# Will this change to a Trainium2 kernel pass its check?

The kernel runs 3 model parts in a row (vitl, musicgen, llama1b) on the 8 cores of one Trainium2 chip. It is written with Tile and Bass and kept as a source tree under src/, which a build step joins into one file. The check builds it, runs it in the instruction-level simulator with the race detector on, and compares the outputs with a reference. The source before the change passes.

## The change

~~~diff
--- a/src/common/consts.py
+++ b/src/common/consts.py
@@ -33,8 +33,10 @@
     for name in ("picks", "pick16", "odd", "own"):
         t = v.memset(c[name][:], 0.0)
     t.then_inc(s.dve, 1)
-    v.wait_ge(s.dve, n.dve + 2)
-    v.wait_ge(s.gp, n.gp + 2)
+    return n._replace(gp=n.gp + 3, dve=n.dve + 2)
+def build_picks(k, n):
+    nc, c, s = k.nc, k.sb, k.s
+    v = nc.vector
     with nc.allow_low_precision("sums of one 1 and zeros"):
         for i in range(NT):
             v.reduce_sum(c["picks"][:, i, J * i : J * i + J], c["ident"][:].rearrange("p (r j) -> p j r", j=J), axis=AX.X)
@@ -43,5 +45,5 @@
         src = c["ident"][:, 64 * h : 64 * h + 32].rearrange("p (i j o) -> p i j o", i=2, o=2)[:, :, :, 1]
         t = v.tensor_copy(c["odd"][:, h, :16].rearrange("p (i j) -> p i j", j=8), src)
     t.then_inc(s.dve, 1)
-    return n._replace(gp=n.gp + 3, dve=n.dve + 3)
+    return n._replace(dve=n.dve + 1)
 
--- a/src/common/mlp.py
+++ b/src/common/mlp.py
@@ -5,7 +5,7 @@
 DOWN = (7, 1, 2, 3, 4, 5)
 def up(k, n, w, first, parts, piece, leave):
     nc, sb, s = k.nc, k.sb, k.s
-    warm.idle(k, 14)
+    warm.idle(k, 8)
     nc.tensor.wait_ge(s.dve, n.dve)
     for a in range(2):
         slot = (piece + a) % AG_SLOTS
@@ -26,17 +26,24 @@
     nc, sb, s = k.nc, k.sb, k.s
     for load in range(first, first + parts):
         nc.tensor.wait_ge(s.load[load % RING], 16 * (load // RING + 1))
-    nc.tensor.wait_ge(*hidden)
     if tell:
         nc.gpsimd.wait_ge(s.pe, n.pe)
         exchange.tell(k, s.ag_free, release=[sb[f"ag{piece_in % AG_SLOTS}"][:], sb[f"ag{(piece_in + 1) % AG_SLOTS}"][:]])
         n = n._replace(tx=n.tx + 1)
+    def product(i, h, m):
+        return nc.tensor.matmul(k.ps[:, DOWN[2 * i + h], :], lhsT=sb["hid"][:, m, 128 * i : 128 * i + 128], rhs=sb[w][:, m, HALF * h : HALF * h + HALF], start=m == 0, stop=m == 3)
+    for h in range(2):
+        for m in range(3):
+            if h == 0:
+                nc.tensor.wait_ge(*hidden(m))
+            product(0, h, m)
+    nc.tensor.wait_ge(*hidden(3))
     for i in range(NT):
         for h in range(2):
+            for m in range(3 if i == 0 else 0, 4):
+                t = product(i, h, m)
+            t.then_inc(s.pe, 1)
             bank = k.ps[:, DOWN[2 * i + h], :]
-            for m in range(4):
-                t = nc.tensor.matmul(bank, lhsT=sb["hid"][:, m, 128 * i : 128 * i + 128], rhs=sb[w][:, m, HALF * h : HALF * h + HALF], start=m == 0, stop=m == 3)
-            t.then_inc(s.pe, 1)
             engine, copy, sem = (nc.vector, nc.vector.tensor_copy, s.dve) if h == 0 else (nc.scalar, nc.scalar.copy, s.act)
             engine.wait_ge(s.pe, n.pe + 2 * i + h + 1)
             copy(sb["part"][:, i, HALF * h : HALF * h + HALF], bank).then_inc(sem, 1)
@@ -47,7 +54,7 @@
             nc.gpsimd.wait_ge(s.rs_free, 16 * ((piece + i) // RS_SLOTS))
         exchange.scatter(k, sb[f"rs{slot}"][:], sb["part"][:, i, :], s.rs[slot], "R (S j) c -> S (R j) c")
     nc.tensor.wait_ge(s.dve, n.dve + 1)
-    warm.idle(k, 12)
+    warm.idle(k, 6)
     return n._replace(pe=n.pe + 6, act=n.act + 3, dve=n.dve + 3, tx=n.tx + 3)
 def collect(k, n, piece, tell):
     nc, sb, s = k.nc, k.sb, k.s
--- a/src/common/norm_rows.py
+++ b/src/common/norm_rows.py
@@ -29,7 +29,7 @@
     nc.gpsimd.tensor_tensor(mv[low, 3:4], mv[low, 2:3], sb["neghalf"][low, :], ALU.pow).then_inc(s.gp, 1)
     for a in range(2):
         nc.tensor.matmul(k.ps[:, 1 + a, 0:256], lhsT=shift, rhs=sb["sel8"][:, 2 * a : 2 * a + 2, :, :].rearrange("q k n l -> q (k n l)"), start=True, stop=False)
-    warm.idle(k, 9)
+    warm.idle(k, 6)
     nc.tensor.wait_ge(s.dve, n.dve + 7)
     for a in range(2):
         for b in range(2):
--- a/src/common/qkv.py
+++ b/src/common/qkv.py
@@ -1,6 +1,6 @@
 from src.common.sems import RING
 from src.common.shapes import ACT, ALU, KT, T, natural
-def run(k, n, w, first, rhs, order, when, bias=None):
+def run(k, n, w, first, rhs, order, when, banks, bias=None):
     nc, sb, s = k.nc, k.sb, k.s
     for j, name in enumerate(w):
         nc.tensor.wait_ge(s.load[(first + j) % RING], 16 * ((first + j) // RING + 1))
@@ -8,7 +8,7 @@
             if j == 0:
                 for sem, value in when.get(kk, ()):
                     nc.tensor.wait_ge(sem, value)
-            src, acc = rhs(kk), k.ps[:, 4 + j, :T]
+            src, acc = rhs(kk), k.ps[:, banks[j], :T]
             if len(src.shape) > 2:
                 acc = natural(acc)
             t = nc.tensor.matmul(acc, lhsT=sb[name][:, kk, :], rhs=src, start=a == 0, stop=a == KT - 1)
@@ -23,10 +23,10 @@
     nc.scalar.wait_ge(s.pe, n.pe + 1)
     for h in range(2):
         H = slice(64 * h, 64 * h + 64)
-        leave("act", sb["q2"][H, h, :], k.ps[H, 4, :T], 0, H).then_inc(s.act, 1)
+        leave("act", sb["q2"][H, h, :], k.ps[H, banks[0], :T], 0, H).then_inc(s.act, 1)
     nc.vector.wait_ge(s.pe, n.pe + 2)
-    leave("dve", sb["kT"][:], k.ps[:, 5, :T], 1, slice(0, 128)).then_inc(s.dve, 1)
+    leave("dve", sb["kT"][:], k.ps[:, banks[1], :T], 1, slice(0, 128)).then_inc(s.dve, 1)
     nc.scalar.wait_ge(s.pe, n.pe + 3)
-    leave("act", sb["vT"][:], k.ps[:, 6, :T], 2, slice(0, 128)).then_inc(s.act, 1)
+    leave("act", sb["vT"][:], k.ps[:, banks[2], :T], 2, slice(0, 128)).then_inc(s.act, 1)
     return n._replace(pe=n.pe + 3, act=n.act + 3, dve=n.dve + 1)
 
--- a/src/llama1b/config.py
+++ b/src/llama1b/config.py
@@ -1,5 +1,5 @@
 EPS = 1e-6
-GATE, UP, DOWN = 28, 32, 36
+GATE, UP, DOWN = 36, 44, 52
 VEC = 4
 SLOTS, OUT = 128, 96
 CHUNKS = 4
--- a/src/llama1b/down.py
+++ b/src/llama1b/down.py
@@ -9,7 +9,7 @@
     slot = lambda c: sb[f"rs{cfg.REDUCE + c // 2}"][:, HALF * (c % 2) : HALF * (c % 2) + HALF]
     for c in range(cfg.CHUNKS):
         nc.tensor.matmul(k.ps[32 * c : 32 * c + 32, 0, :], lhsT=sb["odd"][:, c % 2, :], rhs=sb["y1"][:], start=True, stop=False)
-    for load in range(cfg.DOWN, cfg.DOWN + 4):
+    for load in range(cfg.DOWN, cfg.DOWN + 8):
         nc.tensor.wait_ge(s.load[load % RING], 16 * (load // RING + 1))
     nc.tensor.wait_ge(s.dve, n.dve)
     for c in range(cfg.CHUNKS):
--- a/src/llama1b/gate_up.py
+++ b/src/llama1b/gate_up.py
@@ -9,27 +9,25 @@
         engine.wait_ge(s.dve, n.dve)
         engine.tensor_tensor(sb[f"lh{half}"][:], sb["lhall"][:], g, ALU.mult).then_inc(sem, 1)
     slots = lambda t: t.rearrange("p r (i j) -> p i r j", i=2)
-    for m in range(8):
-        for up in range(2):
-            acc = k.ps[:, 3 + 2 * (m % 2) + up, 0:128]
-            if m == 0:
-                for load in range(cfg.UP if up else cfg.GATE, (cfg.UP if up else cfg.GATE) + 4):
+    acc = lambda up, m: k.ps[:, 3 + 2 * up + m % 2, 128 * (m // 2) : 128 * (m // 2) + 128]
+    for up, (w, first) in enumerate((("l_wgate", cfg.GATE), ("l_wup", cfg.UP))):
+        for m in range(8):
+            if m >= 2:
+                nc.tensor.wait_ge(*((s.dve, n.dve + m) if up else (s.act, n.act + m - 1)))
+            for kk in range(16):
+                if m == 0 and kk % 2 == 0:
+                    load = first + kk // 2
                     nc.tensor.wait_ge(s.load[load % RING], 16 * (load // RING + 1))
-            if m >= 2 and not up:
-                nc.tensor.wait_ge(s.dve, n.dve + m)
-            for kk in range(16):
                 if m == 0 and not up and kk % 8 == 0:
                     nc.tensor.wait_ge(*((s.gp, n.gp + 1) if kk else (s.dve, n.dve + 1)))
-                t = nc.tensor.matmul(acc.rearrange("p (i r j) -> p i r j", i=2, r=8), lhsT=sb["l_wup" if up else "l_wgate"][:, kk, 128 * m : 128 * m + 128],
+                t = nc.tensor.matmul(acc(up, m).rearrange("p (i r j) -> p i r j", i=2, r=8), lhsT=sb[w][:, kk, 128 * m : 128 * m + 128],
                                      rhs=slots(sb[f"lh{kk // 8}"][:, :, kk % 8, :]), start=kk == 0, stop=kk == 15)
             t.then_inc(s.pe, 1)
-        gate, up_acc = (k.ps[:, 3 + 2 * (m % 2) + up, 0:128] for up in range(2))
-        nc.scalar.wait_ge(s.pe, n.pe + 2 * m + 1)
-        if m >= 2:
-            nc.scalar.wait_ge(s.dve, n.dve + m)
-        nc.scalar.activation(sb["sl"][:, m % 2, :], gate, ACT.Silu).then_inc(s.act, 1)
-        nc.vector.wait_ge(s.pe, n.pe + 2 * m + 2)
+    for m in range(8):
+        nc.scalar.wait_ge(s.pe, n.pe + m + 1)
+        nc.scalar.activation(sb["sl"][:, m, :], acc(0, m), ACT.Silu).then_inc(s.act, 1)
+        nc.vector.wait_ge(s.pe, n.pe + 8 + m + 1)
         nc.vector.wait_ge(s.act, n.act + m + 1)
-        nc.vector.tensor_tensor(sb["hidT"][:, m, :], up_acc, sb["sl"][:, m % 2, :], ALU.mult).then_inc(s.dve, 1)
+        nc.vector.tensor_tensor(sb["hidT"][:, m, :], acc(1, m), sb["sl"][:, m, :], ALU.mult).then_inc(s.dve, 1)
     return n._replace(pe=n.pe + 16, act=n.act + 8, dve=n.dve + 9, gp=n.gp + 1)
 
--- a/src/llama1b/norm.py
+++ b/src/llama1b/norm.py
@@ -30,7 +30,7 @@
     v.tensor_copy(mv[up, 3:4], mv[low, 3:4]).then_inc(s.dve, 1)
     v.wait_ge(s.dve, n.dve + 6)
     v.tensor_scalar(sb["scale"][:, 0:32].rearrange("p (h t) -> p h t", h=2), sb["odd"][:, :, :16], mv[:, 3:4], None, ALU.mult).then_inc(s.dve, 1)
-    warm.idle(k, 10)
+    warm.idle(k, 6)
     nc.tensor.wait_ge(s.dve, n.dve + 7)
     for q in range(4):
         t = nc.tensor.matmul(k.ps[:, 1, 32 * q : 32 * q + 32], lhsT=y1[:, 128 * q : 128 * q + 128], rhs=sb["scale"][:, 0:32], start=True, stop=True)
--- a/src/llama1b/plan.py
+++ b/src/llama1b/plan.py
@@ -7,14 +7,14 @@
     "l_wgate": ([128, 16, 1024], BF, 0), "l_wup": ([128, 16, 1024], BF, 32 * KB), "l_wdn": ([128, 8, 2048], BF, 64 * KB)}
 FRONT, FRONT_END = arena.stack(plan.LAYERS, [
     ("lh", [128, KT, 16], BF), ("lhall", [128, CORES, KT, 16], BF), ("lh0", [128, CORES, KT, 16], BF), ("lh1", [128, CORES, KT, 16], BF),
-    ("sl", [128, 2, 128], BF), ("hidT", [128, 8, 128], BF), ("fin", [128, HALF], BF)])
+    ("sl", [128, 8, 128], BF), ("hidT", [128, 8, 128], BF), ("fin", [128, HALF], BF)])
 BACK, BACK_END = arena.stack(plan.TABLE["q2"][2], [("lpart", [128, 2048], BF), *((f"y2_{c}", [128, HALF], BF) for c in range(cfg.CHUNKS))])
 assert BACK_END <= plan.TABLE["rec"][2]
 GAIN, END = arena.stack(plan.LAYERS + 21 * KB, [("gv", [16, 128], BF), ("gcol", [128, 16], FP)])
 TABLE = WEIGHTS | FRONT | BACK | GAIN
 def loads(k):
     rows = ((cfg.GATE, "l_wgate", "gate"), (cfg.UP, "l_wup", "up"), (cfg.DOWN, "l_wdn", "down"))
-    return [x for at, name, c in rows for x in parts(at, k.sb[name][:], tiles(k.io["llama1b_w_" + c]), 4)]
+    return [x for at, name, c in rows for x in parts(at, k.sb[name][:], tiles(k.io["llama1b_w_" + c]), 8)]
 def vectors(k):
     return [(k.sb["gv"][:], k.io["llama1b_g_m"].rearrange("(k p) -> k p", p=128))]
 
--- a/src/musicgen/attention.py
+++ b/src/musicgen/attention.py
@@ -4,8 +4,8 @@
 from src.musicgen import config as cfg
 def run(k, n):
     s, sb = k.s, k.sb
-    warm.idle(k, 14)
-    n = qkv.run(k, n, ("m_wq", "m_wk", "m_wv"), cfg.WQ, lambda kk: tile(k, cfg.GATHER_IN, kk), PIECE_TILES[0] + PIECE_TILES[1], arrivals(k, cfg.GATHER_IN))
+    warm.idle(k, 8)
+    n = qkv.run(k, n, ("m_wq", "m_wk", "m_wv"), cfg.WQ, lambda kk: tile(k, cfg.GATHER_IN, kk), PIECE_TILES[0] + PIECE_TILES[1], arrivals(k, cfg.GATHER_IN), (4, 5, 6))
     n = attend.run(k, n, causal=True)
     k.nc.gpsimd.wait_ge(s.dve, n.dve)
     exchange.scatter(k, sb["mixall1"][:, :384].rearrange("p (r l) -> p r l", r=8), sb["mixT"][:], s.mix[1], "R p S t -> S p R t")
--- a/src/musicgen/config.py
+++ b/src/musicgen/config.py
@@ -1,7 +1,7 @@
 EPS = 1e-5
 MK = 6
-MEM, WCK, WCV = 8, 9, 10
-WQ, WO, WCQ, WCO, WUP, WDN = 15, 18, 20, 22, 24, 26
+MEM, WCK, WCV = 10, 11, 12
+WQ, WO, WCQ, WCO, WUP, WDN = 17, 20, 24, 28, 32, 34
 VEC = 3
 GATHER_IN, GATHER_MLP, REDUCE = 2, 4, 3
 
--- a/src/musicgen/cross.py
+++ b/src/musicgen/cross.py
@@ -7,7 +7,7 @@
     nc, sb, s = k.nc, k.sb, k.s
     nc.tensor.wait_ge(s.act, n.act - 1)
     nc.tensor.wait_ge(s.dve, n.dve - 1)
-    for load in (cfg.WCQ, cfg.WCQ + 1):
+    for load in range(cfg.WCQ, cfg.WCQ + 4):
         nc.tensor.wait_ge(s.load[load % RING], 16 * (load // RING + 1))
     for r in range(CORES):
         for a, kk in enumerate(ORDER):
--- a/src/musicgen/mlp.py
+++ b/src/musicgen/mlp.py
@@ -8,7 +8,7 @@
         nc.scalar.wait_ge(s.pe, n.pe + m + 1)
         nc.scalar.activation(sb["hid"][:, m, :], k.ps[:, 3 + m, :T], ACT.Gelu_apprx_tanh).then_inc(s.act, 1)
     n = mlp.up(k, n, "m_wup", cfg.WUP, 2, cfg.GATHER_MLP, leave)._replace(act=n.act + 4)
-    n = mlp.down(k, n, "m_wdn", cfg.WDN, 2, cfg.REDUCE, (s.act, n.act), piece_in=cfg.GATHER_MLP, tell=False)
+    n = mlp.down(k, n, "m_wdn", cfg.WDN, 2, cfg.REDUCE, lambda m: (s.act, n.act - 3 + m), piece_in=cfg.GATHER_MLP, tell=False)
     nc.scalar.preload_act_table(ACT.Silu)
     return n
 
--- a/src/musicgen/plan.py
+++ b/src/musicgen/plan.py
@@ -22,9 +22,9 @@
             Load(cfg.WCK, sb["m_wck"][:], tiles(io["musicgen_w_ck"])), Load(cfg.WCV, sb["m_wcv"][:], tiles(io["musicgen_w_cv"]))]
 def loads(k):
     sb, io = k.sb, k.io
-    two = lambda at, c: parts(at, sb["m_w" + c][:], tiles(io["musicgen_w_" + {"up": "up", "dn": "down"}.get(c, c)]), 2)
+    some = lambda at, c, count: parts(at, sb["m_w" + c][:], tiles(io["musicgen_w_" + {"dn": "down"}.get(c, c)]), count)
     out = [Load(cfg.WQ + j, sb["m_w" + c][:], tiles(io["musicgen_w_" + c])) for j, c in enumerate("qkv")]
-    return out + two(cfg.WO, "o") + two(cfg.WCQ, "cq") + two(cfg.WCO, "co") + two(cfg.WUP, "up") + two(cfg.WDN, "dn")
+    return out + some(cfg.WO, "o", 4) + some(cfg.WCQ, "cq", 4) + some(cfg.WCO, "co", 4) + some(cfg.WUP, "up", 2) + some(cfg.WDN, "dn", 2)
 def vectors(k):
     io, sb, out = k.io, k.sb, []
     for i, c in enumerate("acm"):
--- a/src/musicgen/project.py
+++ b/src/musicgen/project.py
@@ -4,7 +4,7 @@
     nc, s, sb = k.nc, k.s, k.sb
     rows.residual(k, ["y0"])
     nc.tensor.wait_ge(s.mix[1], 16)
-    n = rows.project(k, n, "mixall1", "m_wo", cfg.WO, 2)
+    n = rows.project(k, n, "mixall1", "m_wo", cfg.WO, 4)
     src = k.ps[:, rows.BANK, :]
     n = norm_rows.run(k, n, src, (s.pe, n.pe), cfg.EPS, sb["gain2"][:], sb["shift2"][:], sb["mine0"])
     nc.scalar.wait_ge(s.dve, n.dve - 3)
--- a/src/musicgen/project_cross.py
+++ b/src/musicgen/project_cross.py
@@ -5,7 +5,7 @@
     nc, s, sb = k.nc, k.s, k.sb
     rows.residual(k, ["hi", "lo"])
     nc.tensor.wait_ge(s.dve, n.dve)
-    n = rows.project(k, n, "cmix", "m_wco", cfg.WCO, 2)
+    n = rows.project(k, n, "cmix", "m_wco", cfg.WCO, 4)
     src = k.ps[:, rows.BANK, :]
     n = norm_rows.run(k, n, src, (s.pe, n.pe), cfg.EPS, sb["gain3"][:], sb["shift3"][:], sb["mine1"])
     n = send(k, n, "mine1", cfg.GATHER_MLP)
--- a/src/schedule.py
+++ b/src/schedule.py
@@ -17,28 +17,28 @@
     nc, s = k.nc, k.s
     with section(k, "vitl", s.done[0]):
         nc.scalar.preload_act_table_set(EXP_LN)
-        stream.issue(k, w[0:8])
+        stream.issue(k, w[0:10])
         stream.vectors(k, nc.scalar, v_cfg.VEC_IN, v_plan.vectors_in(k))
         n = consts.build(k, n)
         nc.scalar.wait_ge(s.dve, 2)
         stream.vectors(k, nc.scalar, v_cfg.VEC_OWN, own_rows(k))
         stream.vectors(k, nc.scalar, v_cfg.VEC_MID, v_plan.vectors_mid(k))
         nc.tensor.wait_ge(s.dve, 1)
-        warm.idle(k, 24)
+        warm.idle(k, 16)
         n = v_norm.run(k, n)
         nc.gpsimd.wait_ge(s.pe, n.pe)
         exchange.tell(k, s.entered, release=[k.sb["x"][:], k.sb["xn"][:]])
         n = n._replace(tx=1)
-        stream.issue(k, w[8:15], after=[(s.pe, n.pe)])
+        stream.issue(k, w[10:20], after=[(s.pe, n.pe)])
         n = v_attention.run(k, n)
         n = m_source.run(k, n)
-        warm.idle(k, 8)
-        stream.issue(k, w[15:19], after=[(s.mix[0], 16)])
+        warm.idle(k, 4)
+        stream.issue(k, w[20:22], after=[(s.mix[0], 16)])
         stream.vectors(k, nc.sync, m_cfg.VEC, m_plan.vectors(k))
         n = v_project.run(k, n)
-        stream.issue(k, w[19:21], after=[(s.ag[1], 16)])
+        stream.issue(k, w[22:25], after=[(s.ag[1], 16)])
         n = v_mlp.run(k, n)
-        stream.issue(k, w[21:22], after=[(s.rs[2], 16)])
+        stream.issue(k, w[25:26], after=[(s.rs[2], 16)])
         n = v_out.run(k, n)
         close(k, n)
     return n
@@ -46,20 +46,21 @@
     nc, s = k.nc, k.s
     with section(k, "musicgen", s.done[1], [(s.stored[0], "y0all")]):
         n = m_norm.run(k, n)
+        nc.gpsimd.wait_ge(s.ag[3], 16)
         n = outputs.send(k, n, "y0", "y0all", s.rows[0])
-        stream.issue(k, w[22:28], after=[(s.ag[3], 16)])
+        stream.issue(k, w[26:32], after=[(s.ag[3], 16)])
         n = m_attention.run(k, n)
-        warm.idle(k, 10)
+        warm.idle(k, 5)
         nc.gpsimd.wait_ge(s.rows[0], 96)
         nc.gpsimd.nop().then_inc(s.stored[0], 1)
-        stream.issue(k, w[28:33], after=[(s.mix[1], 16)])
+        stream.issue(k, w[32:44], after=[(s.mix[1], 16)])
         n = m_project.run(k, n)
         n = m_cross.queries(k, n)
         n = m_cross.run(k, n)
         n = m_project_cross.run(k, n)
-        stream.issue(k, w[33:35], after=[(s.ag[1], 32)])
+        stream.issue(k, w[44:48], after=[(s.ag[1], 32)])
         n = m_mlp.run(k, n)
-        stream.issue(k, w[35:36], after=[(s.rs[1], 32)])
+        stream.issue(k, w[48:49], after=[(s.rs[1], 32)])
         stream.vectors(k, nc.sync, l_cfg.VEC, l_plan.vectors(k))
         n = m_out.run(k, n)
         close(k, n)
@@ -70,9 +71,10 @@
     with section(k, "llama1b", s.done[2], [(s.stored[1], "y1all")] + [(s.stored[2 + c], f"y2_{c}") for c in chunks]):
         n = l_norm.run(k, n)
         n = l_norm.gain(k, n)
+        nc.gpsimd.wait_ge(s.lh, 16)
         n = outputs.send(k, n, "y1", "y1all", s.rows[1])
-        stream.issue(k, w[36:40], after=[(s.lh, 16)])
-        warm.idle(k, 12)
+        stream.issue(k, w[49:60], after=[(s.lh, 16)])
+        warm.idle(k, 6)
         n = l_gate_up.run(k, n)
         nc.gpsimd.wait_ge(s.rows[1], 96)
         nc.gpsimd.nop().then_inc(s.stored[1], 1)
--- a/src/vitl/attention.py
+++ b/src/vitl/attention.py
@@ -1,10 +1,12 @@
-from src.common import attend, exchange, qkv
+from src.common import attend, consts, exchange, qkv
 from src.common.shapes import ALU, KT
 from src.vitl import config as cfg
+from src.vitl.norm_in import LEAVE, count
 def run(k, n):
     s, sb = k.s, k.sb
-    when = {kk: [(s.act, n.act - 3 + kk // 2)] if kk % 2 == 0 else [(s.dve, n.dve - 3 + kk // 2)] for kk in range(KT)}
-    n = qkv.run(k, n, ("v_wq", "v_wk", "v_wv"), cfg.WQ, lambda kk: sb["hT"][:, kk, :], range(KT), when, bias=sb["vcol"][:, 16:19])
+    when = {kk: [(s.act, n.act - 3 + count(kk, 0)) if e == 0 else (s.dve, n.dve - 5 + count(kk, 1))] for kk, e in enumerate(LEAVE)}
+    n = qkv.run(k, n, ("v_wq", "v_wk", "v_wv"), cfg.WQ, lambda kk: sb["hT"][:, kk, :], range(KT), when, (0, 1, 2), bias=sb["vcol"][:, 16:19])
+    n = consts.build_picks(k, n)
     n = attend.run(k, n, causal=False)
     k.nc.gpsimd.wait_ge(s.dve, n.dve)
     k.nc.gpsimd.wait_ge(s.entered, 16)
--- a/src/vitl/config.py
+++ b/src/vitl/config.py
@@ -1,5 +1,5 @@
 EPS = 1e-5
-X, WQ, WO, WUP, WDN = 0, 3, 6, 11, 13
+X, WQ, WO, WUP, WDN = 0, 3, 6, 13, 15
 VEC_IN, VEC_OWN, VEC_MID = 0, 1, 2
 SIGMOID = 1.702
 
--- a/src/vitl/mlp.py
+++ b/src/vitl/mlp.py
@@ -14,7 +14,7 @@
         nc.vector.wait_ge(s.act, n.act + m + 1)
         nc.vector.scalar_tensor_tensor(hid[:, m, :], bank, vcol[:, 19 + m : 20 + m], sig[:, m % 2, :], ALU.add, ALU.mult).then_inc(s.dve, 1)
     n = mlp.up(k, n, "v_wup", cfg.WUP, 2, 0, leave)._replace(act=n.act + 4, dve=n.dve + 4)
-    n = mlp.down(k, n, "v_wdn", cfg.WDN, 2, 0, (s.dve, n.dve), piece_in=0, tell=True)
+    n = mlp.down(k, n, "v_wdn", cfg.WDN, 2, 0, lambda m: (s.dve, n.dve - 3 + m), piece_in=0, tell=True)
     nc.scalar.preload_act_table_set("natural_log_exp_and_others")
     return n
 
--- a/src/vitl/norm_in.py
+++ b/src/vitl/norm_in.py
@@ -1,44 +1,51 @@
-from src.common.shapes import ACT, ALU, KT, NT, narrow
+from src.common.shapes import ACT, ALU, D, KT, NT
 from src.vitl import config as cfg
-NORMED = (8, 12, 13)
-def turned(k, kk):
-    bank, at = kk % 2 + 2 * (kk // 4), 384 * (kk // 2 % 2)
-    return narrow(k, bank)[:, at : at + 384]
+LEAVE = (0, 1, 1, 0, 1, 1, 0, 1)
+def count(k, engine):
+    return sum(e == engine for e in LEAVE[: k + 1])
 def run(k, n):
     nc, sb, s = k.nc, k.sb, k.s
     x, xn, st, mv, vcol = (sb[c] for c in ("x", "xn", "st_in", "mv_in", "vcol"))
     ident = sb["ident"]
-    def norm(i):
-        nc.vector.wait_ge(s.gp, n.gp + i + 1)
-        nc.vector.tensor_scalar(xn[:, i, :], x[:, i, :], mv[:, i, 0:1], mv[:, i, 3:4], ALU.subtract, ALU.mult).then_inc(s.dve, 1)
-    for i in range(NT):
-        nc.vector.wait_ge(s.load[cfg.X + i], 16)
-        nc.vector.bn_stats(st[:, i, 0:6], x[:, i, 0:512])
-        nc.vector.bn_stats(st[:, i, 6:12], x[:, i, 512:1024]).then_inc(s.dve, 1)
-        nc.vector.wait_ge(s.dve, n.dve + 4 * i + 1)
-        nc.vector.bn_aggr(mv[:, i, 0:2], st[:, i, :]).then_inc(s.dve, 1)
-        nc.vector.wait_ge(s.dve, n.dve + 4 * i + 2)
-        nc.vector.tensor_scalar(mv[:, i, 2:3], mv[:, i, 1:2], cfg.EPS, None, ALU.add).then_inc(s.dve, 1)
-        nc.gpsimd.wait_ge(s.dve, n.dve + 4 * i + 3)
-        nc.gpsimd.tensor_tensor(mv[:, i, 3:4], mv[:, i, 2:3], sb["neghalf"][:], ALU.pow).then_inc(s.gp, 1)
-        if i == 0:
-            nc.vector.wait_ge(s.pe, n.pe + 1)
-            nc.vector.tensor_copy(vcol[:, 0:23], narrow(k, 4)[:, 0:23]).then_inc(s.dve, 1)
-        else:
-            norm(i - 1)
-    norm(NT - 1)
+    v, a, g = nc.vector, nc.scalar, nc.gpsimd
+    a.wait_ge(s.load[cfg.X + 2], 16)
+    a.activation(xn[:, 2, :], x[:, 2, :], ACT.Identity, scale=-1.0 / D, accum_out=mv[:, 2, 0:1]).then_inc(s.act, 1)
+    a.wait_ge(s.act, n.act + 1)
+    a.activation(xn[:, 2, :], x[:, 2, :], ACT.Square, bias=mv[:, 2, 0:1], accum_out=mv[:, 2, 1:2]).then_inc(s.act, 1)
+    g.wait_ge(s.act, n.act + 2)
+    g.tensor_scalar(mv[:, 2, 2:3], mv[:, 2, 1:2], 1.0 / D, cfg.EPS, ALU.mult, ALU.add).then_inc(s.gp, 1)
+    g.wait_ge(s.gp, n.gp + 1)
+    g.tensor_tensor(mv[:, 2, 3:4], mv[:, 2, 2:3], sb["neghalf"][:], ALU.pow).then_inc(s.gp, 1)
+    for i in range(2):
+        v.wait_ge(s.load[cfg.X + i], 16)
+        v.bn_stats(st[:, i, 0:6], x[:, i, 0:512])
+        v.bn_stats(st[:, i, 6:12], x[:, i, 512:1024]).then_inc(s.dve, 1)
+        v.wait_ge(s.dve, n.dve + 2 * i + 1)
+        v.bn_aggr(mv[:, i, 0:2], st[:, i, :]).then_inc(s.dve, 1)
+        g.wait_ge(s.dve, n.dve + 2 * i + 2)
+        g.tensor_scalar(mv[:, i, 2:3], mv[:, i, 1:2], cfg.EPS, None, ALU.add).then_inc(s.gp, 1)
+        g.wait_ge(s.gp, n.gp + 2 * i + 3)
+        g.tensor_tensor(mv[:, i, 3:4], mv[:, i, 2:3], sb["neghalf"][:], ALU.pow).then_inc(s.gp, 1)
+    for at, i, op in ((2, 2, ALU.add), (4, 0, ALU.subtract), (6, 1, ALU.subtract)):
+        v.wait_ge(s.gp, n.gp + at)
+        v.tensor_scalar(xn[:, i, :], x[:, i, :], mv[:, i, 0:1], mv[:, i, 3:4], op, ALU.mult).then_inc(s.dve, 1)
+    v.wait_ge(s.pe, n.pe + 1)
+    v.tensor_copy(vcol[:, 0:23], k.ps[:, 7, 384:407]).then_inc(s.dve, 1)
     nc.tensor.wait_ge(s.gp, n.gp - 1)
     nc.tensor.wait_ge(s.vec[cfg.VEC_IN], 16 * 6)
-    nc.tensor.transpose(narrow(k, 4)[:, 0:23], sb["vp"][:], ident[:23, :23]).then_inc(s.pe, 1)
-    for i in range(NT):
-        nc.tensor.wait_ge(s.dve, n.dve + NORMED[i])
+    nc.tensor.matmul(k.ps[:, 7, 384:407], lhsT=sb["vp"][:], rhs=ident[:23, :23], start=True, stop=True).then_inc(s.pe, 1)
+    for a_, i in enumerate((2, 0, 1)):
+        nc.tensor.wait_ge(s.dve, n.dve + 5 + a_ + (i == 1))
         for kk in range(KT):
-            t = nc.tensor.transpose(turned(k, kk)[:, 128 * i : 128 * i + 128], xn[:, i, 128 * kk : 128 * kk + 128], ident[:])
+            t = nc.tensor.matmul(k.ps[:, kk, 128 * i : 128 * i + 128], lhsT=xn[:, i, 128 * kk : 128 * kk + 128], rhs=ident[:], start=True, stop=True)
         t.then_inc(s.pe, 1)
-    nc.scalar.wait_ge(s.pe, n.pe + 4)
-    nc.vector.wait_ge(s.pe, n.pe + 4)
-    for kk in range(0, KT, 2):
-        nc.scalar.activation(sb["hT"][:, kk, :], turned(k, kk), ACT.Identity, bias=vcol[:, 8 + kk : 9 + kk], scale=vcol[:, kk : kk + 1]).then_inc(s.act, 1)
-        nc.vector.tensor_scalar(sb["hT"][:, kk + 1, :], turned(k, kk + 1), vcol[:, kk + 1 : kk + 2], vcol[:, 9 + kk : 10 + kk], ALU.mult, ALU.add).then_inc(s.dve, 1)
-    return n._replace(pe=n.pe + 4, act=n.act + 4, dve=n.dve + 17, gp=n.gp + 3)
+    a.wait_ge(s.pe, n.pe + 4)
+    v.wait_ge(s.pe, n.pe + 4)
+    for kk, engine in enumerate(LEAVE):
+        gain, bias, src = vcol[:, kk : kk + 1], vcol[:, 8 + kk : 9 + kk], k.ps[:, kk, 0:384]
+        if engine == 0:
+            a.activation(sb["hT"][:, kk, :], src, ACT.Identity, bias=bias, scale=gain).then_inc(s.act, 1)
+        else:
+            v.tensor_scalar(sb["hT"][:, kk, :], src, gain, bias, ALU.mult, ALU.add).then_inc(s.dve, 1)
+    return n._replace(pe=n.pe + 4, act=n.act + 5, dve=n.dve + 13, gp=n.gp + 6)
 
--- a/src/vitl/plan.py
+++ b/src/vitl/plan.py
@@ -19,7 +19,7 @@
     sb, io = k.sb, k.io
     out = [Load(cfg.X + i, sb["x"][:, i, :], io["vitl_x"][128 * i : 128 * i + 128, :]) for i in range(NT)]
     out += [Load(cfg.WQ + j, sb["v_w" + c][:], tiles(io["vitl_w_" + c])) for j, c in enumerate("qkv")]
-    return out + parts(cfg.WO, sb["v_wo"][:], tiles(io["vitl_w_o"]), 2)
+    return out + parts(cfg.WO, sb["v_wo"][:], tiles(io["vitl_w_o"]), 4)
 def loads_mlp(k):
     sb, io = k.sb, k.io
     return parts(cfg.WUP, sb["v_wup"][:], tiles(io["vitl_w_up"]), 2) + parts(cfg.WDN, sb["v_wdn"][:], tiles(io["vitl_w_down"]), 2)
--- a/src/vitl/project.py
+++ b/src/vitl/project.py
@@ -7,7 +7,7 @@
     nc.tensor.wait_ge(s.vec[cfg.VEC_MID], 16 * 5)
     rows.residual(k, ["own"], "v_bo")
     nc.tensor.wait_ge(s.mix[0], 16)
-    n = rows.project(k, n, "mixall0", "v_wo", cfg.WO, 2)
+    n = rows.project(k, n, "mixall0", "v_wo", cfg.WO, 4)
     src = k.ps[:, rows.BANK, :]
     n = norm_rows.run(k, n, src, (s.pe, n.pe), cfg.EPS, sb["gain0"][:], sb["shift0"][:], sb["mine0"])
     n = send(k, n, "mine0", 0)
~~~

## Review

The change renumbers the weight loads behind v_wo (which still starts at load 6), moves build_picks into vitl attention, and gives the QKV products of vitl banks 0, 1 and 2. The first question is how the whole run is ordered: what does src/schedule.py place before and after each issue of loads, and on which waits do those issues stand?

~~~text
$ cat -n src/schedule.py | sed -n '1,80p'
1	from concourse import bass
2	from src.common import consts, exchange, outputs, stream, warm
3	from src.common.section import close, section
4	from src.common.shapes import HALF, J, NT
5	from src.llama1b import config as l_cfg, down as l_down, gate_up as l_gate_up, norm as l_norm, plan as l_plan
6	from src.musicgen import attention as m_attention, config as m_cfg, cross as m_cross, mlp as m_mlp, norm_in as m_norm
7	from src.musicgen import out as m_out, plan as m_plan, project as m_project, project_cross as m_project_cross, source as m_source
8	from src.vitl import attention as v_attention, config as v_cfg, mlp as v_mlp, norm_in as v_norm, out as v_out, plan as v_plan, project as v_project
9	EXP_LN = "natural_log_exp_and_others"
10	def own_rows(k):
11	    pid = k.nc.scalar.partition_id()
12	    x, own = k.io["vitl_x"], k.sb["own"]
13	    return [(own[64 * h + J * i : 64 * h + J * i + J, :], x[bass.ds(pid * J + 128 * i, J), HALF * h : HALF * h + HALF]) for i in range(NT) for h in range(2)]
14	def loads(k):
15	    return stream.check(v_plan.loads_front(k) + m_plan.loads_source(k) + v_plan.loads_mlp(k) + m_plan.loads(k) + l_plan.loads(k))
16	def vitl(k, n, w):
17	    nc, s = k.nc, k.s
18	    with section(k, "vitl", s.done[0]):
19	        nc.scalar.preload_act_table_set(EXP_LN)
20	        stream.issue(k, w[0:8])
21	        stream.vectors(k, nc.scalar, v_cfg.VEC_IN, v_plan.vectors_in(k))
22	        n = consts.build(k, n)
23	        nc.scalar.wait_ge(s.dve, 2)
24	        stream.vectors(k, nc.scalar, v_cfg.VEC_OWN, own_rows(k))
25	        stream.vectors(k, nc.scalar, v_cfg.VEC_MID, v_plan.vectors_mid(k))
26	        nc.tensor.wait_ge(s.dve, 1)
27	        warm.idle(k, 24)
28	        n = v_norm.run(k, n)
29	        nc.gpsimd.wait_ge(s.pe, n.pe)
30	        exchange.tell(k, s.entered, release=[k.sb["x"][:], k.sb["xn"][:]])
31	        n = n._replace(tx=1)
32	        stream.issue(k, w[8:15], after=[(s.pe, n.pe)])
33	        n = v_attention.run(k, n)
34	        n = m_source.run(k, n)
35	        warm.idle(k, 8)
36	        stream.issue(k, w[15:19], after=[(s.mix[0], 16)])
37	        stream.vectors(k, nc.sync, m_cfg.VEC, m_plan.vectors(k))
38	        n = v_project.run(k, n)
39	        stream.issue(k, w[19:21], after=[(s.ag[1], 16)])
40	        n = v_mlp.run(k, n)
41	        stream.issue(k, w[21:22], after=[(s.rs[2], 16)])
42	        n = v_out.run(k, n)
43	        close(k, n)
44	    return n
45	def musicgen(k, n, w):
46	    nc, s = k.nc, k.s
47	    with section(k, "musicgen", s.done[1], [(s.stored[0], "y0all")]):
48	        n = m_norm.run(k, n)
49	        n = outputs.send(k, n, "y0", "y0all", s.rows[0])
50	        stream.issue(k, w[22:28], after=[(s.ag[3], 16)])
51	        n = m_attention.run(k, n)
52	        warm.idle(k, 10)
53	        nc.gpsimd.wait_ge(s.rows[0], 96)
54	        nc.gpsimd.nop().then_inc(s.stored[0], 1)
55	        stream.issue(k, w[28:33], after=[(s.mix[1], 16)])
56	        n = m_project.run(k, n)
57	        n = m_cross.queries(k, n)
58	        n = m_cross.run(k, n)
59	        n = m_project_cross.run(k, n)
60	        stream.issue(k, w[33:35], after=[(s.ag[1], 32)])
61	        n = m_mlp.run(k, n)
62	        stream.issue(k, w[35:36], after=[(s.rs[1], 32)])
63	        stream.vectors(k, nc.sync, l_cfg.VEC, l_plan.vectors(k))
64	        n = m_out.run(k, n)
65	        close(k, n)
66	    return n
67	def llama1b(k, n, w):
68	    nc, s = k.nc, k.s
69	    chunks = range(l_cfg.CHUNKS)
70	    with section(k, "llama1b", s.done[2], [(s.stored[1], "y1all")] + [(s.stored[2 + c], f"y2_{c}") for c in chunks]):
71	        n = l_norm.run(k, n)
72	        n = l_norm.gain(k, n)
73	        n = outputs.send(k, n, "y1", "y1all", s.rows[1])
74	        stream.issue(k, w[36:40], after=[(s.lh, 16)])
75	        warm.idle(k, 12)
76	        n = l_gate_up.run(k, n)
77	        nc.gpsimd.wait_ge(s.rows[1], 96)
78	        nc.gpsimd.nop().then_inc(s.stored[1], 1)
79	        n = l_down.run(k, n)
80	        for c in chunks:
~~~

The lines showed that the issues after the first follow fixed waits (pe, mix, ag, rs, lh), and that m_wq to m_wv, by the diff now loads 17 to 19, move to the issue after v_norm. What do stream.issue and stream.check do with order, queue and ring semaphore?

~~~text
$ grep -rnE . src/common/stream.py
1:from typing import Any, NamedTuple
2:from src.common.sems import RING
3:class Load(NamedTuple):
4:    n: int
5:    dst: Any
6:    src: Any
7:def check(loads):
8:    assert [x.n for x in loads] == list(range(len(loads)))
9:    return loads
10:def issue(k, loads, after=()):
11:    for sem, value in after:
12:        k.nc.sync.wait_ge(sem, value)
13:    for n, dst, src in loads:
14:        if n >= RING:
15:            k.nc.sync.wait_ge(k.s.load[n % RING], 16 * (n // RING))
16:        k.nc.sync.dma_start(out=dst, in_=src).then_inc(k.s.load[n % RING], 16)
17:def vectors(k, engine, batch, pairs):
18:    for dst, src in pairs:
19:        engine.dma_start(out=dst, in_=src).then_inc(k.s.vec[batch], 16)
20:def tiles(w):
21:    return w.rearrange("(k p) m -> p k m", p=128)
22:def parts(first, dst, src, count):
23:    step = dst.shape[1] // count
24:    return [Load(first + a, dst[:, step * a : step * a + step, :], src[:, step * a : step * a + step, :]) for a in range(count)]
~~~

stream.py showed that load n waits for load n minus RING on sync and increments s.load[n % RING]; consumers do not figure in that wait. Next, memory: which offsets do the tables give the tiles?

~~~text
$ grep -rnE 'KB|stack\(|TABLE|assert|\[128, |\[\d+, |RING|_SLOTS|END|LAYERS' src
src/main.py:18:    sb = arena.place_all(consts.TABLE, plan.TABLE, v_plan.TABLE, m_plan.TABLE, l_plan.TABLE)
src/vitl/plan.py:2:from src.common.arena import BF, FP, KB
src/vitl/plan.py:3:from src.common.plan import LAYERS
src/vitl/plan.py:8:    "v_wq": ([128, KT, 128], BF, 0), "v_wk": ([128, KT, 128], BF, 2 * KB), "v_wv": ([128, KT, 128], BF, 4 * KB),
src/vitl/plan.py:9:    "v_wo": ([128, KT, D], BF, 6 * KB), "v_wup": ([128, KT, 512], BF, 22 * KB), "v_wdn": ([128, 4, D], BF, 30 * KB),
src/vitl/plan.py:11:X_AT, XN_AT, HT_AT = LAYERS, LAYERS + 6 * KB, LAYERS + 12 * KB
src/vitl/plan.py:12:OTHERS, END = arena.stack(LAYERS + 18 * KB, [
src/vitl/plan.py:13:    ("own", [128, HALF], BF), ("vp", [23, 128], BF), ("vcol", [128, 24], FP), ("bup_s", [128, 4], FP),
src/vitl/plan.py:14:    ("st_in", [128, NT, 12], FP), ("mv_in", [128, NT, 4], FP),
src/vitl/plan.py:16:TABLE = WEIGHTS | OTHERS | {
src/vitl/plan.py:17:    "x": ([128, NT, D], BF, X_AT), "xn": ([128, NT, D], BF, XN_AT), "hT": ([128, KT, T], BF, HT_AT)}
src/musicgen/cross.py:2:from src.common.sems import RING
src/musicgen/cross.py:11:        nc.tensor.wait_ge(s.load[load % RING], 16 * (load // RING + 1))
src/musicgen/source.py:2:from src.common.sems import RING
src/musicgen/source.py:8:        nc.tensor.wait_ge(s.load[load % RING], 16 * (load // RING + 1))
src/musicgen/plan.py:2:from src.common.arena import BF, KB
src/musicgen/plan.py:3:from src.common.plan import LAYERS
src/musicgen/plan.py:8:    "m_wck": ([128, cfg.MK, 128], BF, 38 * KB), "m_wcv": ([128, cfg.MK, 128], BF, 38 * KB + 1536),
src/musicgen/plan.py:9:    "m_wq": ([128, KT, 128], BF, 41 * KB), "m_wk": ([128, KT, 128], BF, 43 * KB), "m_wv": ([128, KT, 128], BF, 45 * KB),
src/musicgen/plan.py:10:    "m_wo": ([128, KT, D], BF, 47 * KB), "m_wcq": ([128, KT, D], BF, 63 * KB), "m_wco": ([128, KT, D], BF, 79 * KB),
src/musicgen/plan.py:11:    "m_wup": ([128, KT, 512], BF, 96 * KB), "m_wdn": ([128, 4, D], BF, 104 * KB),
src/musicgen/plan.py:13:OTHERS, END = arena.stack(LAYERS, [
src/musicgen/plan.py:14:    ("mem", [128, 128 * cfg.MK], BF), ("memT", [128, cfg.MK, 128], BF), ("kvmine", [128, 2, 128], BF),
src/musicgen/plan.py:15:    ("kv", [128, CORES, 2, 128], BF), ("cq", [128, CORES, 2, 64], BF), ("cp", [128, CORES, 2, OWN], BF),
src/musicgen/plan.py:16:    ("ctop", [128, CORES], BF), ("ctopT", [CORES, 2, 64], BF), ("crec", [128, CORES, OWN], arena.FP),
src/musicgen/plan.py:17:    ("cmix", [128, CORES * OWN + 16], BF), ("y1all", [128, NT, D], BF)])
src/musicgen/plan.py:18:TABLE = WEIGHTS | OTHERS
src/common/arena.py:2:KB = 1024
src/common/arena.py:3:WEIGHTS = 112 * KB
src/common/arena.py:5:STATE = CONSTS + 8 * KB
src/common/arena.py:6:END = 206 * KB
src/common/arena.py:11:        nc.alloc_sbuf_tensor("arena", [128, END + 32], U8)
src/common/arena.py:12:        self.psum = nc.alloc_psum_tensor("banks", [128, BANKS, 512], F32)
src/common/arena.py:17:        assert offset % 32 == 0 and offset + size <= END, (name, offset, size)
src/common/arena.py:28:def stack(start, rows):
src/common/stream.py:2:from src.common.sems import RING
src/common/stream.py:8:    assert [x.n for x in loads] == list(range(len(loads)))
src/common/stream.py:14:        if n >= RING:
src/common/stream.py:15:            k.nc.sync.wait_ge(k.s.load[n % RING], 16 * (n // RING))
src/common/stream.py:16:        k.nc.sync.dma_start(out=dst, in_=src).then_inc(k.s.load[n % RING], 16)
(103 lines in all)
~~~

Tables: m_wq to m_wv occupy 41 to 47 KB of the weights; cut at 40, the list missed common/plan.py, so neighbours stay open. Hazards: banks 0 to 2 reused while q, k or v leaves; picks and odd built late; down starting before hidden(3); bank 7 shared in v_norm; larger sl; gpsimd blocked at ag[3]. Which banks does attend write first, after which waits?

~~~text
$ cat -n src/common/attend.py | sed -n '1,80p'
1	from src.common.shapes import ACT, ALU, AX, NT, T, by_token, narrow, natural
2	KEYED = ((6, 0, 1), (2, 3, 4))
3	SCALE = 0.125
4	def run(k, n, causal):
5	    nc, sb, s = k.nc, k.sb, k.s
6	    q2, kT, p, v, top, topT = (sb[c] for c in ("q2", "kT", "p", "v", "top", "topT"))
7	    lo = lambda b: 128 * b if causal else 0
8	    def scores(h, i):
9	        w = 128 * (i + 1) if causal else T
10	        bank = k.ps[:, 3 * h + i, :]
11	        t = nc.tensor.matmul(bank[:, :w], lhsT=q2[:, h, 128 * i : 128 * i + 128], rhs=kT[:, :w], start=True, stop=not causal)
12	        if causal:
13	            t = nc.tensor.matmul(bank[:, 128 * i : w], lhsT=sb["ident"][:], rhs=sb["mask_qk"][:], start=False, stop=True)
14	        t.then_inc(s.pe, 1)
15	    def keyed(h, b):
16	        bank = k.ps[:, KEYED[h][b], :]
17	        nc.tensor.matmul(bank[:, lo(b) : T], lhsT=kT[:, 128 * b : 128 * b + 128], rhs=q2[:, h, lo(b) :], start=True, stop=False)
18	        if causal:
19	            nc.tensor.matmul(bank[:, lo(b) : lo(b) + 128], lhsT=sb["ident"][:], rhs=sb["mask_kq"][:], start=False, stop=False)
20	    def fold(h, b):
21	        bank = k.ps[:, KEYED[h][b], :]
22	        for i in range(lo(b) // 128, NT):
23	            t = nc.tensor.matmul(bank[:, 128 * i : 128 * i + 128], lhsT=sb["minus3"][:, i, :], rhs=topT[:, h, :], start=False, stop=i == NT - 1)
24	        t.then_inc(s.pe, 1)
25	    def turn_top(h):
26	        nc.tensor.transpose(narrow(k, 7)[0:3, 512 + 128 * h : 640 + 128 * h], top[:, h, 0:3], sb["ident"][:]).then_inc(s.pe, 1)
27	    def weigh(h):
28	        H = slice(64 * h, 64 * h + 64)
29	        for b in range(NT):
30	            nc.tensor.wait_ge(s.act, n.act + 2 + 3 * h + b)
31	            nc.tensor.matmul(k.ps[H, 5, lo(b) : T], lhsT=v[:, b, H], rhs=p[:, h, b, lo(b) :], start=b == 0, stop=b == NT - 1)
32	            t = nc.tensor.matmul(k.ps[H, 6, lo(b) : T], lhsT=sb["ones"][:], rhs=p[:, h, b, lo(b) :], start=b == 0, stop=b == NT - 1)
33	        return t
34	    nc.tensor.wait_ge(s.act, n.act - 1)
35	    nc.tensor.wait_ge(s.dve, n.dve)
36	    for h in range(2):
37	        for i in range(NT):
38	            scores(h, i)
39	    nc.tensor.wait_ge(s.act, n.act)
40	    for i in range(NT):
41	        t = nc.tensor.transpose(narrow(k, 7)[:, 128 * i : 128 * i + 128], sb["vT"][:, 128 * i : 128 * i + 128], sb["ident"][:])
42	    t.then_inc(s.pe, 1)
43	    for b in range(NT):
44	        if b:
45	            nc.tensor.wait_ge(s.dve, n.dve + b)
46	        keyed(0, b)
47	    nc.tensor.wait_ge(s.dve, n.dve + 3)
48	    nc.tensor.wait_ge(s.act, n.act + 1)
49	    turn_top(0)
50	    keyed(1, 0)
51	    nc.tensor.wait_ge(s.dve, n.dve + 5)
52	    for b in range(NT):
53	        fold(0, b)
54	    keyed(1, 1)
55	    nc.tensor.wait_ge(s.dve, n.dve + 6)
56	    keyed(1, 2)
57	    nc.tensor.wait_ge(s.dve, n.dve + 7)
58	    turn_top(1)
59	    nc.tensor.wait_ge(s.dve, n.dve + 8)
60	    for b in range(NT):
61	        fold(1, b)
62	    weigh(0)
63	    weigh(1).then_inc(s.pe, 1)
64	    def maxima(h, i):
65	        w = 128 * (i + 1) if causal else T
66	        nc.vector.wait_ge(s.pe, n.pe + 3 * h + i + 1)
67	        nc.vector.reduce_max(top[:, h, i : i + 1], k.ps[:, 3 * h + i, :w], axis=AX.X).then_inc(s.dve, 1)
68	    def topT_out(h):
69	        nc.vector.wait_ge(s.pe, n.pe + 8 + 4 * h)
70	        nc.vector.tensor_copy(topT[:, h, :], narrow(k, 7)[0:3, 512 + 128 * h : 640 + 128 * h]).then_inc(s.dve, 1)
71	    for i in range(NT):
72	        maxima(0, i)
73	    maxima(1, 0)
74	    topT_out(0)
75	    maxima(1, 1)
76	    maxima(1, 2)
77	    topT_out(1)
78	    nc.vector.wait_ge(s.act, n.act + 9)
79	    nc.vector.tensor_tensor(by_token(sb["mixT"][:]), natural(k.ps[:, 5, :T]), natural(sb["rec"][:]), ALU.mult).then_inc(s.dve, 1)
80	    nc.scalar.wait_ge(s.pe, n.pe + 7)
~~~

attend, lines 34 to 39: the PE waits for s.act n.act-1 and s.dve n.dve, writes scores into banks 0 to 5, then waits for n.act. With v in bank 2, scores(0, 2) may meet an unread v. Which increments count, and what lies between the products and leaves in src/common/qkv.py?

~~~text
$ cat -n src/common/qkv.py | sed -n '1,40p'
1	from src.common.sems import RING
2	from src.common.shapes import ACT, ALU, KT, T, natural
3	def run(k, n, w, first, rhs, order, when, bias=None):
4	    nc, sb, s = k.nc, k.sb, k.s
5	    for j, name in enumerate(w):
6	        nc.tensor.wait_ge(s.load[(first + j) % RING], 16 * ((first + j) // RING + 1))
7	        for a, kk in enumerate(order):
8	            if j == 0:
9	                for sem, value in when.get(kk, ()):
10	                    nc.tensor.wait_ge(sem, value)
11	            src, acc = rhs(kk), k.ps[:, 4 + j, :T]
12	            if len(src.shape) > 2:
13	                acc = natural(acc)
14	            t = nc.tensor.matmul(acc, lhsT=sb[name][:, kk, :], rhs=src, start=a == 0, stop=a == KT - 1)
15	        t.then_inc(s.pe, 1)
16	    def leave(engine, dst, src, j, rows):
17	        if bias is None:
18	            return nc.scalar.copy(dst, src) if engine == "act" else nc.vector.tensor_copy(dst, src)
19	        b = bias[rows, j : j + 1]
20	        if engine == "act":
21	            return nc.scalar.activation(dst, src, ACT.Identity, bias=b)
22	        return nc.vector.tensor_scalar(dst, src, b, None, ALU.add)
23	    nc.scalar.wait_ge(s.pe, n.pe + 1)
24	    for h in range(2):
25	        H = slice(64 * h, 64 * h + 64)
26	        leave("act", sb["q2"][H, h, :], k.ps[H, 4, :T], 0, H).then_inc(s.act, 1)
27	    nc.vector.wait_ge(s.pe, n.pe + 2)
28	    leave("dve", sb["kT"][:], k.ps[:, 5, :T], 1, slice(0, 128)).then_inc(s.dve, 1)
29	    nc.scalar.wait_ge(s.pe, n.pe + 3)
30	    leave("act", sb["vT"][:], k.ps[:, 6, :T], 2, slice(0, 128)).then_inc(s.act, 1)
31	    return n._replace(pe=n.pe + 3, act=n.act + 3, dve=n.dve + 1)
~~~

The same lines of attend left open whether the s.dve wait carries the read of v, since build_picks now adds the last of those increments. Does a line of src/common/consts.py, among those that become build_picks, wait on the scalar engine?

~~~text
$ cat -n src/common/consts.py | sed -n '1,50p'
1	from src.common import arena
2	from src.common.arena import BF, FP
3	from src.common.shapes import ALU, AX, J, NT
4	NEG = -(2.0 ** 100)
5	TABLE, _END = arena.stack(arena.CONSTS, [
6	    ("ident", [128, 128], BF), ("mask_qk", [128, 128], BF), ("mask_kq", [128, 128], BF), ("ones", [128, 64], BF),
7	    ("picks", [128, NT, 64], BF), ("half2", [2, 2, 64], BF), ("sel8", [8, 4, 2, 64], BF), ("minus3", [3, 3, 128], BF),
8	    ("minus8", [8, 8, 128], BF), ("pick16", [128, 32], BF), ("odd", [128, 2, 32], BF), ("neghalf", [128, 1], FP), ("zeros", [128, 512], BF)])
9	assert _END <= arena.STATE
10	def diagonal(nc, t, pattern, value):
11	    nc.gpsimd.affine_select(t, t, pattern, ALU.not_equal, value, base=0, channel_multiplier=1)
12	def build(k, n):
13	    nc, c, s = k.nc, k.sb, k.s
14	    g = nc.gpsimd
15	    g.memset(c["ident"][:], 0.0)
16	    for name in ("half2", "minus3", "mask_qk", "mask_kq", "sel8", "minus8", "q2"):
17	        g.memset(c[name][:], 0.0)
18	    g.memset(c["neghalf"][:], -0.5).then_inc(s.gp, 1)
19	    g.wait_ge(s.gp, n.gp + 1)
20	    g.affine_select(c["ident"][:], c["ident"][:], [[-1, 128]], ALU.not_equal, 1.0, base=0, channel_multiplier=1).then_inc(s.gp, 1)
21	    diagonal(nc, c["minus3"][:], [[-1, 3], [0, 128]], -1.0)
22	    diagonal(nc, c["half2"][:], [[-1, 2], [0, 64]], 1.0)
23	    diagonal(nc, c["minus8"][:], [[-1, 8], [0, 128]], -1.0)
24	    diagonal(nc, c["sel8"][:], [[-1, 4], [-4, 2], [0, 64]], 1.0)
25	    for q, name in ((1, "mask_qk"), (-1, "mask_kq")):
26	        t = g.affine_select(c[name][:], c[name][:], [[-q, 128]], ALU.is_ge, NEG, base=0, channel_multiplier=q)
27	    t.then_inc(s.gp, 1)
28	    v = nc.vector
29	    v.memset(c["zeros"][:], 0.0).then_inc(s.dve, 1)
30	    v.memset(c["ones"][:], 1.0)
31	    for name in ("mixall0", "mixall1"):
32	        v.memset(c[name][:, 384:], 0.0)
33	    for name in ("picks", "pick16", "odd", "own"):
34	        t = v.memset(c[name][:], 0.0)
35	    t.then_inc(s.dve, 1)
36	    v.wait_ge(s.dve, n.dve + 2)
37	    v.wait_ge(s.gp, n.gp + 2)
38	    with nc.allow_low_precision("sums of one 1 and zeros"):
39	        for i in range(NT):
40	            v.reduce_sum(c["picks"][:, i, J * i : J * i + J], c["ident"][:].rearrange("p (r j) -> p j r", j=J), axis=AX.X)
41	        v.reduce_sum(c["pick16"][:, :16].rearrange("p (i j) -> p i j", j=8), c["ident"][:].rearrange("p (i r j) -> p i j r", i=2, j=8), axis=AX.X)
42	    for h in range(2):
43	        src = c["ident"][:, 64 * h : 64 * h + 32].rearrange("p (i j o) -> p i j o", i=2, o=2)[:, :, :, 1]
44	        t = v.tensor_copy(c["odd"][:, h, :16].rearrange("p (i j) -> p i j", j=8), src)
45	    t.then_inc(s.dve, 1)
46	    return n._replace(gp=n.gp + 3, dve=n.dve + 3)
~~~

qkv line 30: v leaves on the scalar engine after s.pe n.pe+3 alone; consts lines 38 to 45 hold no scalar wait, so no wait read so far orders scores(0, 2) after that leave. An earlier fault could still come first: where do lib/concourse files report races?

~~~text
$ grep -rnE 'race_detect|RaceDetect|race detector|[Dd]ata race|vector clock|happens.before' lib/concourse
(library or docs, not printed)
~~~

The attend hazard stands on lines read; banks held by other code are still open. Which lines of src/common write or read PSUM through k.ps, or use the BANK, picks, odd and accum_out names?

~~~text
$ grep -rnE 'k\.ps\[|BANK =|def idle|def narrow|accum_out|"picks"|"odd"' src/common
src/common/warm.py:1:BANK = 7
src/common/warm.py:2:def idle(k, products, bank=BANK):
src/common/warm.py:5:        k.nc.tensor.matmul(k.ps[:, bank, :], lhsT=z[:, 0:128], rhs=z[:], start=True, stop=True)
src/common/section.py:11:        listed[(done, 5)] = [k.sb[t][:] for t in sorted(k.sb.used - {t for _, t in stored})] + [k.ps[:]]
src/common/norm_rows.py:31:        nc.tensor.matmul(k.ps[:, 1 + a, 0:256], lhsT=shift, rhs=sb["sel8"][:, 2 * a : 2 * a + 2, :, :].rearrange("q k n l -> q (k n l)"), start=True, stop=False)
src/common/norm_rows.py:37:            t = nc.tensor.matmul(k.ps[:, 1 + a, 128 * b : 128 * b + 128], lhsT=hg[:, at : at + 128], rhs=scale[:], start=False, stop=b == 1)
src/common/norm_rows.py:41:                k.ps[:, 1 + a, 0:256].rearrange("p (b n l) -> p b n l", b=2, n=2)[:, :, :, :OWN])
src/common/mlp.py:18:                t = nc.tensor.matmul(natural(k.ps[:, 3 + m, :T]), lhsT=sb[w][:, kk, 128 * m : 128 * m + 128],
src/common/mlp.py:36:            bank = k.ps[:, DOWN[2 * i + h], :]
src/common/mlp.py:58:            t = nc.tensor.matmul(k.ps[64 * h : 64 * h + 64, 0, :], lhsT=sb["picks"][:, i, :], rhs=sb[f"rs{slot}"][:, HALF * h : HALF * h + HALF], start=False, stop=i == NT - 1)
src/common/rows.py:3:BANK = 0
src/common/rows.py:7:        nc.tensor.matmul(k.ps[:, BANK, :], lhsT=sb["ident"][:], rhs=sb[t][:], start=a == 0, stop=False)
src/common/rows.py:9:        nc.tensor.matmul(k.ps[:, BANK, :], lhsT=sb["half2"][:].rearrange("q n l -> q (n l)"), rhs=sb[bias][:], start=False, stop=False)
src/common/rows.py:17:            t = nc.tensor.matmul(k.ps[half(h), BANK, :], lhsT=sb[src][:, OWN * kk : OWN * kk + 64],
src/common/consts.py:7:    ("picks", [128, NT, 64], BF), ("half2", [2, 2, 64], BF), ("sel8", [8, 4, 2, 64], BF), ("minus3", [3, 3, 128], BF),
src/common/consts.py:8:    ("minus8", [8, 8, 128], BF), ("pick16", [128, 32], BF), ("odd", [128, 2, 32], BF), ("neghalf", [128, 1], FP), ("zeros", [128, 512], BF)])
src/common/consts.py:33:    for name in ("picks", "pick16", "odd", "own"):
src/common/consts.py:40:            v.reduce_sum(c["picks"][:, i, J * i : J * i + J], c["ident"][:].rearrange("p (r j) -> p j r", j=J), axis=AX.X)
src/common/consts.py:44:        t = v.tensor_copy(c["odd"][:, h, :16].rearrange("p (i j) -> p i j", j=8), src)
src/common/attend.py:10:        bank = k.ps[:, 3 * h + i, :]
src/common/attend.py:16:        bank = k.ps[:, KEYED[h][b], :]
src/common/attend.py:21:        bank = k.ps[:, KEYED[h][b], :]
src/common/attend.py:31:            nc.tensor.matmul(k.ps[H, 5, lo(b) : T], lhsT=v[:, b, H], rhs=p[:, h, b, lo(b) :], start=b == 0, stop=b == NT - 1)
src/common/attend.py:32:            t = nc.tensor.matmul(k.ps[H, 6, lo(b) : T], lhsT=sb["ones"][:], rhs=p[:, h, b, lo(b) :], start=b == 0, stop=b == NT - 1)
src/common/attend.py:67:        nc.vector.reduce_max(top[:, h, i : i + 1], k.ps[:, 3 * h + i, :w], axis=AX.X).then_inc(s.dve, 1)
src/common/attend.py:79:    nc.vector.tensor_tensor(by_token(sb["mixT"][:]), natural(k.ps[:, 5, :T]), natural(sb["rec"][:]), ALU.mult).then_inc(s.dve, 1)
src/common/attend.py:85:            nc.scalar.activation(p[:, h, b, lo(b) :], k.ps[:, KEYED[h][b], lo(b) : T], ACT.Exp, scale=SCALE).then_inc(s.act, 1)
src/common/attend.py:87:    nc.scalar.activation(sb["rec"][:], k.ps[:, 6, :T], ACT.Ln).then_inc(s.act, 1)
src/common/shapes.py:33:def narrow(k, bank):
src/common/shapes.py:34:    return k.ps[:, bank, :].bitcast(BF16)
src/common/qkv.py:11:            src, acc = rhs(kk), k.ps[:, 4 + j, :T]
src/common/qkv.py:26:        leave("act", sb["q2"][H, h, :], k.ps[H, 4, :T], 0, H).then_inc(s.act, 1)
src/common/qkv.py:28:    leave("dve", sb["kT"][:], k.ps[:, 5, :T], 1, slice(0, 128)).then_inc(s.dve, 1)
src/common/qkv.py:30:    leave("act", sb["vT"][:], k.ps[:, 6, :T], 2, slice(0, 128)).then_inc(s.act, 1)
~~~

The lib list pointed to race_detector.pyi; the src list gave warm BANK 7, rows BANK 0, norm_rows banks 1 and 2, and attend 0 to 6. Is a race judged on ordering edges or only on times, per lines 1 to 75 of race_detector.pyi?

~~~text
$ cat -n lib/concourse/race_detector.pyi | sed -n '1,75p'
(library or docs, not printed)
~~~

v_norm precedes attend, so a fault in it could come first. The new v_norm sums with accum_out in scalar activations; do the library lines say that this overwrites its destination or adds to it?

~~~text
$ grep -rnE 'accum_out|accumulate_out|Square\b' lib/concourse/bass.py
(library or docs, not printed)
~~~

The diff lets down write banks 7 and 1 before hidden(3), and the src list shows norm_rows leaving through banks 1 and 2 and warm.idle in bank 7. Which waits in src/common/mlp.py stand ahead of these products?

~~~text
$ cat -n src/common/mlp.py | sed -n '1,64p'
1	from src.common import exchange, warm
2	from src.common.norm_rows import PIECE_TILES
3	from src.common.sems import AG_SLOTS, RING, RS_SLOTS
4	from src.common.shapes import D, HALF, NT, T, by_token, natural
5	DOWN = (7, 1, 2, 3, 4, 5)
6	def up(k, n, w, first, parts, piece, leave):
7	    nc, sb, s = k.nc, k.sb, k.s
8	    warm.idle(k, 14)
9	    nc.tensor.wait_ge(s.dve, n.dve)
10	    for a in range(2):
11	        slot = (piece + a) % AG_SLOTS
12	        nc.tensor.wait_ge(s.ag[slot], 16 * ((piece + a) // AG_SLOTS + 1))
13	        if a == 0:
14	            for load in range(first, first + parts):
15	                nc.tensor.wait_ge(s.load[load % RING], 16 * (load // RING + 1))
16	        for m in range(4):
17	            for q, kk in enumerate(PIECE_TILES[a]):
18	                t = nc.tensor.matmul(natural(k.ps[:, 3 + m, :T]), lhsT=sb[w][:, kk, 128 * m : 128 * m + 128],
19	                                     rhs=by_token(sb[f"ag{slot}"][:, :, q, :]), start=a + q == 0, stop=a * q == 3)
20	            if a:
21	                t.then_inc(s.pe, 1)
22	    for m in range(4):
23	        leave(m)
24	    return n._replace(pe=n.pe + 4)
25	def down(k, n, w, first, parts, piece, hidden, piece_in, tell):
26	    nc, sb, s = k.nc, k.sb, k.s
27	    for load in range(first, first + parts):
28	        nc.tensor.wait_ge(s.load[load % RING], 16 * (load // RING + 1))
29	    nc.tensor.wait_ge(*hidden)
30	    if tell:
31	        nc.gpsimd.wait_ge(s.pe, n.pe)
32	        exchange.tell(k, s.ag_free, release=[sb[f"ag{piece_in % AG_SLOTS}"][:], sb[f"ag{(piece_in + 1) % AG_SLOTS}"][:]])
33	        n = n._replace(tx=n.tx + 1)
34	    for i in range(NT):
35	        for h in range(2):
36	            bank = k.ps[:, DOWN[2 * i + h], :]
37	            for m in range(4):
38	                t = nc.tensor.matmul(bank, lhsT=sb["hid"][:, m, 128 * i : 128 * i + 128], rhs=sb[w][:, m, HALF * h : HALF * h + HALF], start=m == 0, stop=m == 3)
39	            t.then_inc(s.pe, 1)
40	            engine, copy, sem = (nc.vector, nc.vector.tensor_copy, s.dve) if h == 0 else (nc.scalar, nc.scalar.copy, s.act)
41	            engine.wait_ge(s.pe, n.pe + 2 * i + h + 1)
42	            copy(sb["part"][:, i, HALF * h : HALF * h + HALF], bank).then_inc(sem, 1)
43	        nc.gpsimd.wait_ge(s.dve, n.dve + i + 1)
44	        nc.gpsimd.wait_ge(s.act, n.act + i + 1)
45	        slot = (piece + i) % RS_SLOTS
46	        if piece + i >= RS_SLOTS:
47	            nc.gpsimd.wait_ge(s.rs_free, 16 * ((piece + i) // RS_SLOTS))
48	        exchange.scatter(k, sb[f"rs{slot}"][:], sb["part"][:, i, :], s.rs[slot], "R (S j) c -> S (R j) c")
49	    nc.tensor.wait_ge(s.dve, n.dve + 1)
50	    warm.idle(k, 12)
51	    return n._replace(pe=n.pe + 6, act=n.act + 3, dve=n.dve + 3, tx=n.tx + 3)
52	def collect(k, n, piece, tell):
53	    nc, sb, s = k.nc, k.sb, k.s
54	    slots = [(piece + i) % RS_SLOTS for i in range(NT)]
55	    for i, slot in enumerate(slots):
56	        nc.tensor.wait_ge(s.rs[slot], 16 * ((piece + i) // RS_SLOTS + 1))
57	        for h in range(2):
58	            t = nc.tensor.matmul(k.ps[64 * h : 64 * h + 64, 0, :], lhsT=sb["picks"][:, i, :], rhs=sb[f"rs{slot}"][:, HALF * h : HALF * h + HALF], start=False, stop=i == NT - 1)
59	    t.then_inc(s.pe, 1)
60	    if tell:
61	        nc.gpsimd.wait_ge(s.pe, n.pe + 1)
62	        exchange.tell(k, s.rs_free, release=[sb[f"rs{slot}"][:] for slot in slots])
63	    return n._replace(pe=n.pe + 1, tx=n.tx + tell)
~~~

The stub says two engines in one PSUM bank and quadrant with nothing ordering them conflict, bytes irrelevant; down's bank 1 and 7 owners stay unsettled. The accum_out lines in bass.py named no activation. Does activation accept accum_out in lib/concourse, and does it overwrite?

~~~text
$ grep -rnE 'def activation\(|acc(umulate)?_flags|accum_out: .*=|activation.*accum|accum.*activation' lib/concourse
(library or docs, not printed)
~~~

The library lists accum_out as an optional argument of activation; those lines did not show whether it overwrites, so that stays open, like down's bank owners and the neighbours in common/plan.py. Two PSUM orders are worked through: v in bank 2, and vcol in bank 7.

## Verdict

1. The change moves vitl's q, k and v from banks 4, 5, 6 to 0, 1, 2. v leaves bank 2 on the scalar engine (qkv line 30), after s.pe n.pe+3.
2. Before: attend lines 34 to 38 wait for s.act n.act-1, which is q2 alone, and s.dve n.dve, then write scores into banks 3h+i, 0 to 5. Bank 6 was first rewritten by keyed(0, 0), after the n.act wait of line 39.
3. Now scores(0, 2) writes bank 2 ahead of that wait. build_picks raises n.dve, but consts lines 38 to 45 hold no scalar wait, so nothing carries the v leave to the PE.
4. Earlier, in v_norm, the vector engine copies vcol from bank 7 (columns 384 to 407) after s.pe n.pe+1; the PE writes bank 7 for tiles 2 and 0 after s.dve n.dve+5 and n.dve+6, before the copy's n.dve+8. Bytes differ, but race_detector.pyi lines 44 to 49 count it as a race when two engines access one bank within one 32-partition quadrant and nothing orders them.
5. Closed: ring order (stream lines 14 to 16); gate_up waits for silu or product m-2 before reusing a bank; hidden(m) counts match the four leaves.
6. Open: accum_out overwrite, neighbours of m_wq and sl, owners of down's banks 7 and 1, the gpsimd wait at ag[3].
7. Steps 3 and 4 weigh most: a data race.

Forecast: data race.

## The check

~~~text
tile_stack_vitl_musicgen_llama1b.py: 40 modules, 1168 lines
E   concourse.bass_interp.WorkerRaceCondition: Worker process crashed during simulation: 1 (exit code 1), 2 (exit code 1), 3 (exit code 1), 4 (exit code 1), 5 (exit code 1), 6 (exit code 1), 7 (exit code 1), 8 (exit code 1)
E   Worker 1 raised bass_rust.PsumBankConflict: PSUM bank conflict (core 0): PE WRITE(banks) and the earlier DVE READ(banks) both use PSUM bank 7, partitions 0-31, and nothing orders them: the earlier instruction is DVE instruction #18 and engine PE is only synchronized with DVE instructions through #15. Two engines may not access one 2048-byte PSUM bank within the same 32-partition quadrant at the same time, reads included and whether or not their bytes overlap (here partitions 0-127 on DVE and 0-127 on PE): the bank is one single-ported RAM per partition and the hardware does not arbitrate. On trn2 the NEFF runs to completion and NRT reports TRAINIUM_NC_ERROR_TYPE_PSUM_COLLISION (NRT_EXEC_COMPLETED_WITH_ERR, code 1004), a colliding read can return corrupted data and a colliding Activation or DVE write is mostly dropped; measured for every pairing of a PE write, an Activation read or write and a DVE read or write in one block, clean across quadrants and across banks. Order the two with a semaphore wait, or put them on different banks. (neuron-cc's scheduler fences such pairs, in a p
E   Prior Instruction I-327 : DVE TensorCopy wait:S[pe]>=1 out=[dt.float32@timed_kernel/vcol_156_set:[[24, 128], [1, 23]]] in=[dt.float32@banks_set+3968:[[4096, 128], [1, 23]]]  update:S[dve]++1 layer=timed_kernel
E   Current Instruction I-339 :  PE Matmult out=[dt.float32@banks_set+3840:[[4096, 128], [1, 128]]] in=[dt.bfloat16@timed_kernel/ident_94_set:[[128, 128], [1, 128]], dt.bfloat16@timed_kernel/xn_163_set+2944:[[3072, 128], [1, 128]]] start_tensor_calc=True stop_tensor_calc=True tile_size=(128, 128) tile_position=(0, 0)  update:S[pe]++1 layer=timed_kernel
E   Prior READ AP: PhysicalAccessPattern(ap=[[4096, 128], [1, 23]], offset=3968, dtype=dt.float32, dynamic_ap_info=None, memref='banks', memsetref='banks_set', shape_register=None, bass_ap=None)
E   Current WRITE AP: PhysicalAccessPattern(ap=[[4096, 128], [1, 128]], offset=3840, dtype=dt.float32, dynamic_ap_info=None, memref='banks', memsetref='banks_set', shape_register=None, bass_ap=None)
E   Prior Instruction Traceback:
E     File "test_sim_stack_vitl_musicgen_llama1b.py", line 1161, in test_tile_stack_vitl_musicgen_llama1b
E       _rtest()
E     File "test_sim_stack_vitl_musicgen_llama1b.py", line 867, in test_tile_stack_vitl_musicgen_llama1b
E       _ret = tile_stack_vitl_musicgen_llama1b_kernel(tc, ins, outs)
E     File "src/main.py:20, in tile_stack_vitl_musicgen_llama1b_kernel
E       schedule__run(common_shapes__Kit(tc, nc, common_sems__allocate(tc), sb, arena.psum, io), common_shapes__Counts(), outs)
E     File "src/schedule.py:90, in schedule__run
E       n = schedule__vitl(k, n, w)
E     File "src/schedule.py:28, in schedule__vitl
E       n = vitl_norm_in__run(k, n)
E     File "src/vitl/norm_in.py:33, in vitl_norm_in__run
E       v.tensor_copy(vcol[:, 0:23], k.ps[:, 7, 384:407]).then_inc(s.dve, 1)
E   Current Instruction Traceback:
E     File "test_sim_stack_vitl_musicgen_llama1b.py", line 1161, in test_tile_stack_vitl_musicgen_llama1b
E       _rtest()
E     File "test_sim_stack_vitl_musicgen_llama1b.py", line 867, in test_tile_stack_vitl_musicgen_llama1b
E       _ret = tile_stack_vitl_musicgen_llama1b_kernel(tc, ins, outs)
E     File "src/main.py:20, in tile_stack_vitl_musicgen_llama1b_kernel
E       schedule__run(common_shapes__Kit(tc, nc, common_sems__allocate(tc), sb, arena.psum, io), common_shapes__Counts(), outs)
E     File "src/schedule.py:90, in schedule__run
E       n = schedule__vitl(k, n, w)
E     File "src/schedule.py:28, in schedule__vitl
E       n = vitl_norm_in__run(k, n)
E     File "src/vitl/norm_in.py:40, in vitl_norm_in__run
E       t = nc.tensor.matmul(k.ps[:, kk, 128 * i : 128 * i + 128], lhsT=xn[:, i, 128 * kk : 128 * kk + 128], rhs=ident[:], start=True, stop=True)
E   (The other workers' errors are in this exception's `raised`, and on stderr.)
1 failed
~~~

## Finding the cause

The check named bank 7: PE tile 2 at norm_in line 40 against the vcol copy at line 33, with PE synchronised through DVE instruction 15. What exact waits and counts stand in the changed src/vitl/norm_in.py, lines 1 to 51, for the copy to be moved ahead of the transposes?

~~~text
$ cat -n src/vitl/norm_in.py | sed -n '1,51p'
1	from src.common.shapes import ACT, ALU, D, KT, NT
2	from src.vitl import config as cfg
3	LEAVE = (0, 1, 1, 0, 1, 1, 0, 1)
4	def count(k, engine):
5	    return sum(e == engine for e in LEAVE[: k + 1])
6	def run(k, n):
7	    nc, sb, s = k.nc, k.sb, k.s
8	    x, xn, st, mv, vcol = (sb[c] for c in ("x", "xn", "st_in", "mv_in", "vcol"))
9	    ident = sb["ident"]
10	    v, a, g = nc.vector, nc.scalar, nc.gpsimd
11	    a.wait_ge(s.load[cfg.X + 2], 16)
12	    a.activation(xn[:, 2, :], x[:, 2, :], ACT.Identity, scale=-1.0 / D, accum_out=mv[:, 2, 0:1]).then_inc(s.act, 1)
13	    a.wait_ge(s.act, n.act + 1)
14	    a.activation(xn[:, 2, :], x[:, 2, :], ACT.Square, bias=mv[:, 2, 0:1], accum_out=mv[:, 2, 1:2]).then_inc(s.act, 1)
15	    g.wait_ge(s.act, n.act + 2)
16	    g.tensor_scalar(mv[:, 2, 2:3], mv[:, 2, 1:2], 1.0 / D, cfg.EPS, ALU.mult, ALU.add).then_inc(s.gp, 1)
17	    g.wait_ge(s.gp, n.gp + 1)
18	    g.tensor_tensor(mv[:, 2, 3:4], mv[:, 2, 2:3], sb["neghalf"][:], ALU.pow).then_inc(s.gp, 1)
19	    for i in range(2):
20	        v.wait_ge(s.load[cfg.X + i], 16)
21	        v.bn_stats(st[:, i, 0:6], x[:, i, 0:512])
22	        v.bn_stats(st[:, i, 6:12], x[:, i, 512:1024]).then_inc(s.dve, 1)
23	        v.wait_ge(s.dve, n.dve + 2 * i + 1)
24	        v.bn_aggr(mv[:, i, 0:2], st[:, i, :]).then_inc(s.dve, 1)
25	        g.wait_ge(s.dve, n.dve + 2 * i + 2)
26	        g.tensor_scalar(mv[:, i, 2:3], mv[:, i, 1:2], cfg.EPS, None, ALU.add).then_inc(s.gp, 1)
27	        g.wait_ge(s.gp, n.gp + 2 * i + 3)
28	        g.tensor_tensor(mv[:, i, 3:4], mv[:, i, 2:3], sb["neghalf"][:], ALU.pow).then_inc(s.gp, 1)
29	    for at, i, op in ((2, 2, ALU.add), (4, 0, ALU.subtract), (6, 1, ALU.subtract)):
30	        v.wait_ge(s.gp, n.gp + at)
31	        v.tensor_scalar(xn[:, i, :], x[:, i, :], mv[:, i, 0:1], mv[:, i, 3:4], op, ALU.mult).then_inc(s.dve, 1)
32	    v.wait_ge(s.pe, n.pe + 1)
33	    v.tensor_copy(vcol[:, 0:23], k.ps[:, 7, 384:407]).then_inc(s.dve, 1)
34	    nc.tensor.wait_ge(s.gp, n.gp - 1)
35	    nc.tensor.wait_ge(s.vec[cfg.VEC_IN], 16 * 6)
36	    nc.tensor.matmul(k.ps[:, 7, 384:407], lhsT=sb["vp"][:], rhs=ident[:23, :23], start=True, stop=True).then_inc(s.pe, 1)
37	    for a_, i in enumerate((2, 0, 1)):
38	        nc.tensor.wait_ge(s.dve, n.dve + 5 + a_ + (i == 1))
39	        for kk in range(KT):
40	            t = nc.tensor.matmul(k.ps[:, kk, 128 * i : 128 * i + 128], lhsT=xn[:, i, 128 * kk : 128 * kk + 128], rhs=ident[:], start=True, stop=True)
41	        t.then_inc(s.pe, 1)
42	    a.wait_ge(s.pe, n.pe + 4)
43	    v.wait_ge(s.pe, n.pe + 4)
44	    for kk, engine in enumerate(LEAVE):
45	        gain, bias, src = vcol[:, kk : kk + 1], vcol[:, 8 + kk : 9 + kk], k.ps[:, kk, 0:384]
46	        if engine == 0:
47	            a.activation(sb["hT"][:, kk, :], src, ACT.Identity, bias=bias, scale=gain).then_inc(s.act, 1)
48	        else:
49	            v.tensor_scalar(sb["hT"][:, kk, :], src, gain, bias, ALU.mult, ALU.add).then_inc(s.dve, 1)
50	    return n._replace(pe=n.pe + 4, act=n.act + 5, dve=n.dve + 13, gp=n.gp + 6)
~~~

The message left the bank 2 order of attend untested, and down's early products in banks 7 and 1 are open. On which engine do the leaves of src/common/norm_rows.py read banks 1 and 2?

~~~text
$ cat -n src/common/norm_rows.py | sed -n '1,60p'
1	from src.common import warm
2	from src.common.shapes import ALU, HALF, OWN
3	PIECE_TILES = ((0, 1, 4, 5), (2, 3, 6, 7))
4	def run(k, n, src, ready, eps, gain, shift, mine, vectors=()):
5	    nc, sb, s = k.nc, k.sb, k.s
6	    st, mv, hg, scale = (sb[c] for c in ("stats", "mv", "hg", "scale"))
7	    up, low = slice(64, 128), slice(0, 64)
8	    v = nc.vector
9	    v.wait_ge(*ready)
10	    if vectors:
11	        v.wait_ge(*vectors)
12	        nc.tensor.wait_ge(*vectors)
13	    v.bn_stats(st[:, 0:6], src).then_inc(s.dve, 1)
14	    v.wait_ge(s.dve, n.dve + 1)
15	    v.tensor_copy(st[low, 6:12], st[up, 0:6]).then_inc(s.dve, 1)
16	    v.wait_ge(s.dve, n.dve + 2)
17	    v.bn_aggr(mv[low, 0:2], st[low, :]).then_inc(s.dve, 1)
18	    v.wait_ge(s.dve, n.dve + 3)
19	    v.tensor_copy(mv[up, 0:1], mv[low, 0:1]).then_inc(s.dve, 1)
20	    v.wait_ge(s.dve, n.dve + 4)
21	    v.scalar_tensor_tensor(hg[:], src, mv[:, 0:1], gain, ALU.subtract, ALU.mult).then_inc(s.dve, 1)
22	    v.wait_ge(s.gp, n.gp + 2)
23	    v.tensor_copy(mv[up, 3:4], mv[low, 3:4]).then_inc(s.dve, 1)
24	    v.wait_ge(s.dve, n.dve + 6)
25	    v.tensor_scalar(scale[:], sb["ident"][:], mv[:, 3:4], None, ALU.mult).then_inc(s.dve, 1)
26	    nc.gpsimd.wait_ge(s.dve, n.dve + 3)
27	    nc.gpsimd.tensor_scalar(mv[low, 2:3], mv[low, 1:2], eps, None, ALU.add).then_inc(s.gp, 1)
28	    nc.gpsimd.wait_ge(s.gp, n.gp + 1)
29	    nc.gpsimd.tensor_tensor(mv[low, 3:4], mv[low, 2:3], sb["neghalf"][low, :], ALU.pow).then_inc(s.gp, 1)
30	    for a in range(2):
31	        nc.tensor.matmul(k.ps[:, 1 + a, 0:256], lhsT=shift, rhs=sb["sel8"][:, 2 * a : 2 * a + 2, :, :].rearrange("q k n l -> q (k n l)"), start=True, stop=False)
32	    warm.idle(k, 6)
33	    nc.tensor.wait_ge(s.dve, n.dve + 7)
34	    for a in range(2):
35	        for b in range(2):
36	            at = 128 * (2 * a + b)
37	            t = nc.tensor.matmul(k.ps[:, 1 + a, 128 * b : 128 * b + 128], lhsT=hg[:, at : at + 128], rhs=scale[:], start=False, stop=b == 1)
38	        t.then_inc(s.pe, 1)
39	    def out(a):
40	        return (mine[:, 4 * a : 4 * a + 4, :].rearrange("p (n b) l -> p b n l", n=2),
41	                k.ps[:, 1 + a, 0:256].rearrange("p (b n l) -> p b n l", b=2, n=2)[:, :, :, :OWN])
42	    nc.scalar.wait_ge(s.pe, n.pe + 1)
43	    nc.scalar.copy(*out(0)).then_inc(s.act, 1)
44	    v.wait_ge(s.pe, n.pe + 2)
45	    v.tensor_copy(*out(1)).then_inc(s.dve, 1)
46	    return n._replace(pe=n.pe + 2, act=n.act + 1, dve=n.dve + 8, gp=n.gp + 2)
47	def keep(k, n, src):
48	    nc, sb, s = k.nc, k.sb, k.s
49	    nc.scalar.copy(sb["hi"][:], src).then_inc(s.act, 1)
50	    nc.vector.wait_ge(s.act, n.act + 1)
51	    nc.vector.tensor_tensor(sb["lo"][:], src, sb["hi"][:], ALU.subtract).then_inc(s.dve, 1)
52	    return n._replace(act=n.act + 1, dve=n.dve + 1)
~~~

The scores of attend write banks 0 to 5 before the n.act wait. Which files of src, outside common, read or write a PSUM bank after the qkv products of vitl, and does m_source or v_project share a bank with a leave?

~~~text
$ grep -rnE 'k\.ps\[|narrow\(|qkv\.run|rows\.BANK' src
src/vitl/norm_in.py:33:    v.tensor_copy(vcol[:, 0:23], k.ps[:, 7, 384:407]).then_inc(s.dve, 1)
src/vitl/norm_in.py:36:    nc.tensor.matmul(k.ps[:, 7, 384:407], lhsT=sb["vp"][:], rhs=ident[:23, :23], start=True, stop=True).then_inc(s.pe, 1)
src/vitl/norm_in.py:40:            t = nc.tensor.matmul(k.ps[:, kk, 128 * i : 128 * i + 128], lhsT=xn[:, i, 128 * kk : 128 * kk + 128], rhs=ident[:], start=True, stop=True)
src/vitl/norm_in.py:45:        gain, bias, src = vcol[:, kk : kk + 1], vcol[:, 8 + kk : 9 + kk], k.ps[:, kk, 0:384]
src/vitl/mlp.py:9:        bank = k.ps[:, 3 + m, :T]
src/vitl/project.py:11:    src = k.ps[:, rows.BANK, :]
src/vitl/attention.py:8:    n = qkv.run(k, n, ("v_wq", "v_wk", "v_wv"), cfg.WQ, lambda kk: sb["hT"][:, kk, :], range(KT), when, (0, 1, 2), bias=sb["vcol"][:, 16:19])
src/vitl/out.py:7:    nc.scalar.copy(sb["y0"][:], k.ps[:, rows.BANK, :]).then_inc(s.act, 1)
src/musicgen/cross.py:14:            t = nc.tensor.matmul(k.ps[:, 3 + r // 4, 48 * (r % 4) : 48 * (r % 4) + 48], lhsT=sb["m_wcq"][:, kk, 128 * r : 128 * r + 128],
src/musicgen/cross.py:22:            copy(sb["cq"][H, 4 * b : 4 * b + 4, h, :OWN], k.ps[H, 3 + b, 0:192].rearrange("p (r l) -> p r l", r=4)).then_inc(sem, 1)
src/musicgen/cross.py:31:        t = nc.tensor.matmul(k.ps[:, 5 + r // 4, 128 * (r % 4) : 128 * (r % 4) + 128], lhsT=cq[:, r, :, :].rearrange("p h l -> p (h l)"),
src/musicgen/cross.py:35:    keyed = lambda r: k.ps[:, 1 + r // 4, 96 * (r % 4) : 96 * (r % 4) + 96].rearrange("p (h l) -> p h l", h=2)
src/musicgen/cross.py:40:        nc.vector.reduce_max(sb["ctop"][:, 4 * b : 4 * b + 4], k.ps[:, 5 + b, :].rearrange("p (r m) -> p r m", r=4), axis=AX.X).then_inc(s.dve, 1)
src/musicgen/cross.py:42:    nc.tensor.transpose(narrow(k, 7)[0:8, 0:128], sb["ctop"][:], sb["ident"][:]).then_inc(s.pe, 1)
src/musicgen/cross.py:44:    nc.vector.tensor_copy(sb["ctopT"][:].rearrange("r h l -> r (h l)"), narrow(k, 7)[0:8, 0:128]).then_inc(s.dve, 1)
src/musicgen/cross.py:52:        nc.scalar.activation(cp[:, 4 * b : 4 * b + 4, :, :].rearrange("p r h l -> p (r h l)"), k.ps[:, 1 + b, 0:384], ACT.Exp, scale=0.125).then_inc(s.act, 1)
src/musicgen/cross.py:58:                nc.tensor.matmul(k.ps[H, 3, 48 * r : 48 * r + 48], lhsT=kv[:, r, 1, H], rhs=cp[:, r, h, :], start=True, stop=True)
src/musicgen/cross.py:59:            t = nc.tensor.matmul(k.ps[H, 4, 192 * b : 192 * b + 192].rearrange("p (r l) -> p r l", r=4), lhsT=sb["ones"][:], rhs=cp[:, 4 * b : 4 * b + 4, h, :], start=True, stop=True)
src/musicgen/cross.py:63:    nc.scalar.activation(flat, k.ps[:, 4, 0:384], ACT.Ln).then_inc(s.act, 1)
src/musicgen/cross.py:67:    nc.vector.tensor_tensor(sb["cmix"][:, 0:384], k.ps[:, 3, 0:384], flat, ALU.mult).then_inc(s.dve, 1)
src/musicgen/source.py:10:        t = nc.tensor.transpose(narrow(k, 3)[:, 128 * m : 128 * m + 128], sb["mem"][:, 128 * m : 128 * m + 128], sb["ident"][:])
src/musicgen/source.py:13:    nc.scalar.copy(sb["memT"][:].rearrange("p m t -> p (m t)"), narrow(k, 3)[:, : 128 * cfg.MK]).then_inc(s.act, 1)
src/musicgen/source.py:18:            t = nc.tensor.matmul(k.ps[:, 4, 128 * part : 128 * part + 128], lhsT=src if part else w, rhs=w if part else src, start=m == 0, stop=m == cfg.MK - 1)
src/musicgen/source.py:21:    nc.vector.tensor_copy(sb["kvmine"][:], k.ps[:, 4, 0:256].rearrange("p (a m) -> p a m", a=2)).then_inc(s.dve, 1)
src/musicgen/mlp.py:9:        nc.scalar.activation(sb["hid"][:, m, :], k.ps[:, 3 + m, :T], ACT.Gelu_apprx_tanh).then_inc(s.act, 1)
src/musicgen/project.py:8:    src = k.ps[:, rows.BANK, :]
src/musicgen/attention.py:8:    n = qkv.run(k, n, ("m_wq", "m_wk", "m_wv"), cfg.WQ, lambda kk: tile(k, cfg.GATHER_IN, kk), PIECE_TILES[0] + PIECE_TILES[1], arrivals(k, cfg.GATHER_IN), (4, 5, 6))
src/musicgen/project_cross.py:9:    src = k.ps[:, rows.BANK, :]
src/musicgen/out.py:8:    nc.scalar.copy(sb["y1"][:], k.ps[:, rows.BANK, :]).then_inc(s.act, 1)
src/common/warm.py:5:        k.nc.tensor.matmul(k.ps[:, bank, :], lhsT=z[:, 0:128], rhs=z[:], start=True, stop=True)
src/common/section.py:11:        listed[(done, 5)] = [k.sb[t][:] for t in sorted(k.sb.used - {t for _, t in stored})] + [k.ps[:]]
src/common/norm_rows.py:31:        nc.tensor.matmul(k.ps[:, 1 + a, 0:256], lhsT=shift, rhs=sb["sel8"][:, 2 * a : 2 * a + 2, :, :].rearrange("q k n l -> q (k n l)"), start=True, stop=False)
src/common/norm_rows.py:37:            t = nc.tensor.matmul(k.ps[:, 1 + a, 128 * b : 128 * b + 128], lhsT=hg[:, at : at + 128], rhs=scale[:], start=False, stop=b == 1)
src/common/norm_rows.py:41:                k.ps[:, 1 + a, 0:256].rearrange("p (b n l) -> p b n l", b=2, n=2)[:, :, :, :OWN])
src/common/mlp.py:18:                t = nc.tensor.matmul(natural(k.ps[:, 3 + m, :T]), lhsT=sb[w][:, kk, 128 * m : 128 * m + 128],
src/common/mlp.py:34:        return nc.tensor.matmul(k.ps[:, DOWN[2 * i + h], :], lhsT=sb["hid"][:, m, 128 * i : 128 * i + 128], rhs=sb[w][:, m, HALF * h : HALF * h + HALF], start=m == 0, stop=m == 3)
src/common/mlp.py:46:            bank = k.ps[:, DOWN[2 * i + h], :]
src/common/mlp.py:65:            t = nc.tensor.matmul(k.ps[64 * h : 64 * h + 64, 0, :], lhsT=sb["picks"][:, i, :], rhs=sb[f"rs{slot}"][:, HALF * h : HALF * h + HALF], start=False, stop=i == NT - 1)
src/common/rows.py:7:        nc.tensor.matmul(k.ps[:, BANK, :], lhsT=sb["ident"][:], rhs=sb[t][:], start=a == 0, stop=False)
src/common/rows.py:9:        nc.tensor.matmul(k.ps[:, BANK, :], lhsT=sb["half2"][:].rearrange("q n l -> q (n l)"), rhs=sb[bias][:], start=False, stop=False)
(68 lines in all)
~~~

norm_in line 33 copies after the three norms, while line 38 lets tiles 2 and 0 start earlier. norm_rows reads bank 1 on scalar and bank 2 on vector; the list shows m_source in banks 3 and 4, while v_project's line names only BANK. Does moving the copy and sending v to bank 6 pass?

The message names PE tile 2 (norm_in line 40, kk 7) against the DVE copy of vcol from bank 7 (line 33). On DVE four statistics increments come first, then norms at +5, +6 and +7 and the copy at +8, but line 38 releases PE for tile 2 at +5 and tile 0 at +6. The change put vcol and tile kk 7 in one bank. With the copy at +5 and PE released at +6, +7 and +8, every transpose follows the copy. The same rule reaches the banks (0, 1, 2) in attention line 8: attend line 34 waits for q2 only, so scores(0, 2) meets the unread v in bank 2. Bank 6 is first rewritten by attend after its n.act wait.

~~~diff
--- a/src/vitl/attention.py
+++ b/src/vitl/attention.py
@@ -5,7 +5,7 @@
 def run(k, n):
     s, sb = k.s, k.sb
     when = {kk: [(s.act, n.act - 3 + count(kk, 0)) if e == 0 else (s.dve, n.dve - 5 + count(kk, 1))] for kk, e in enumerate(LEAVE)}
-    n = qkv.run(k, n, ("v_wq", "v_wk", "v_wv"), cfg.WQ, lambda kk: sb["hT"][:, kk, :], range(KT), when, (0, 1, 2), bias=sb["vcol"][:, 16:19])
+    n = qkv.run(k, n, ("v_wq", "v_wk", "v_wv"), cfg.WQ, lambda kk: sb["hT"][:, kk, :], range(KT), when, (0, 1, 6), bias=sb["vcol"][:, 16:19])
     n = consts.build_picks(k, n)
     n = attend.run(k, n, causal=False)
     k.nc.gpsimd.wait_ge(s.dve, n.dve)
--- a/src/vitl/norm_in.py
+++ b/src/vitl/norm_in.py
@@ -26,16 +26,16 @@
         g.tensor_scalar(mv[:, i, 2:3], mv[:, i, 1:2], cfg.EPS, None, ALU.add).then_inc(s.gp, 1)
         g.wait_ge(s.gp, n.gp + 2 * i + 3)
         g.tensor_tensor(mv[:, i, 3:4], mv[:, i, 2:3], sb["neghalf"][:], ALU.pow).then_inc(s.gp, 1)
+    v.wait_ge(s.pe, n.pe + 1)
+    v.tensor_copy(vcol[:, 0:23], k.ps[:, 7, 384:407]).then_inc(s.dve, 1)
     for at, i, op in ((2, 2, ALU.add), (4, 0, ALU.subtract), (6, 1, ALU.subtract)):
         v.wait_ge(s.gp, n.gp + at)
         v.tensor_scalar(xn[:, i, :], x[:, i, :], mv[:, i, 0:1], mv[:, i, 3:4], op, ALU.mult).then_inc(s.dve, 1)
-    v.wait_ge(s.pe, n.pe + 1)
-    v.tensor_copy(vcol[:, 0:23], k.ps[:, 7, 384:407]).then_inc(s.dve, 1)
     nc.tensor.wait_ge(s.gp, n.gp - 1)
     nc.tensor.wait_ge(s.vec[cfg.VEC_IN], 16 * 6)
     nc.tensor.matmul(k.ps[:, 7, 384:407], lhsT=sb["vp"][:], rhs=ident[:23, :23], start=True, stop=True).then_inc(s.pe, 1)
     for a_, i in enumerate((2, 0, 1)):
-        nc.tensor.wait_ge(s.dve, n.dve + 5 + a_ + (i == 1))
+        nc.tensor.wait_ge(s.dve, n.dve + 6 + a_)
         for kk in range(KT):
             t = nc.tensor.matmul(k.ps[:, kk, 128 * i : 128 * i + 128], lhsT=xn[:, i, 128 * kk : 128 * kk + 128], rhs=ident[:], start=True, stop=True)
         t.then_inc(s.pe, 1)
~~~

The bank 7 conflict will likely be gone, since each transpose waits past the copy of vcol, and v in bank 6 likely meets no score. The kernel likely passes; the open risk is a part of the change, such as the accum_out sums, whose overwrite was not read.

~~~text
tile_stack_vitl_musicgen_llama1b.py: 40 modules, 1168 lines
Relative error of output 0 in the simulator: 3.888e-03
Relative error of output 1 in the simulator: 6.328e-03
Relative error of output 2 in the simulator: 7.626e-03
1 passed
~~~

The fix was run again with one part left out at a time (lines of the changed kernel):
- src/vitl/attention.py:8: needed; without it: E   concourse.bass_interp.WorkerRaceCondition: Worker process crashed during simulation: 1 (exit code 1), 2 (exit code 1), 3 (exit code 1), 4 (exit code 1), 5 (exit code 1), 6 (exit code 1), 7 (exit c
- src/vitl/norm_in.py:29: needed; without it: E   concourse.bass_interp.DeadlockException: Deadlock detected!
- src/vitl/norm_in.py:32: needed; without it: E   concourse.bass_interp.WorkerRaceCondition: Worker process crashed during simulation: 1 (exit code 1), 2 (exit code 1), 3 (exit code 1), 4 (exit code 1), 5 (exit code 1), 6 (exit code 1), 7 (exit c
- src/vitl/norm_in.py:38: needed; without it: E   concourse.bass_interp.WorkerFailure: Worker process crashed during simulation: 1 (exit code 1), 2 (exit code 1), 3 (exit code 1), 4 (exit code 1), 5 (exit code 1), 6 (exit code 1), 7 (exit code 1)

## Why

In the changed src/vitl/norm_in.py, vcol's 23 columns and the kk 7 transposes share PSUM bank 7. DVE's copy of vcol raised s.dve to n.dve+8, but PE was released at n.dve+5 for tile 2 and n.dve+6 for tile 0. The check raised PsumBankConflict between that copy and tile 2's write, although their columns differ. The passing run copies at +5 and releases PE at +6, +7 and +8. That patch also moved v from bank 2 to bank 6, because attend waits for n.act only after scores(0, 2); the run without this part gave a WorkerRaceCondition, whose cut text names no bank.

For vcol and v, what held, in the source before the change and in the passing version, was PE's next write to the bank coming after a wait that covered the other engine's read.

Read before the verdict: src/schedule.py:1-80, src/common/attend.py:1-80, src/common/qkv.py:1-40, src/common/consts.py:1-50, lib/concourse/race_detector.pyi:1-75, src/common/mlp.py:1-64.
